# Will this change to a Trainium2 kernel pass its check?

The kernel runs 3 model parts in a row (falcon, hunyuan, whisper) on the 8 cores of one Trainium2 chip. It is written with Tile and Bass and kept as a source tree under src/, which a build step joins into one file. The check builds it, runs it in the instruction-level simulator with the race detector on, and compares the outputs with a reference. The source before the change passes.

## The change

~~~diff
--- a/src/common/layout.py
+++ b/src/common/layout.py
@@ -12,13 +12,13 @@
     h2=64 * KB,
     x2=80 * KB,
     mix_src=88 * KB,
-    x=92 * KB, xn=100 * KB, h=108 * KB, w_qkv=124 * KB, v=148 * KB, ka=153 * KB, qa=161 * KB, pt=169 * KB,
-    mix=181 * KB, junk=182 * KB,
+    x=92 * KB, xn=100 * KB, h=108 * KB, w_qkv=124 * KB, v=148 * KB, ka=153 * KB, qa=157 * KB, alibi=161 * KB,
+    p=171 * KB, pt=179 * KB, mix=187 * KB,
     w_up2=92 * KB, w_up3=108 * KB, w_down1=124 * KB, w_down2=140 * KB, recv=156 * KB, part=168 * KB,
     rest=181 * KB,
 )
 FALCON_KEPT = [(189 * KB, SHARED[0])]
-FALCON_BANKS = dict(acc=(0, 1), s0=(2,), s1=(3,), st=(4,), pv=(6, 7))
+FALCON_BANKS = dict(acc=(0, 1), s0=(2, 4), s1=(3, 5), t=(6,), pv=(7,), d0=(2,), d1=(3,))
 R4 = 0
 R0 = R4 + 24640
 R5 = R0 + 32768
--- a/src/falcon/attention.py
+++ b/src/falcon/attention.py
@@ -1,102 +1,86 @@
-from src.common.base import ALU, BF, F32, MASKED, P, block
+from src.common.base import ALU, ACTF, BF, F32, MASKED, P, block
 from src.common.evacuate import ACT, DVE, copy, shift
 from src.common.exchange import Move
-from src.common.ordering import no_order
-from src.common.planner import Later, act_us, mm_us
-from src.common.softmax import divide_by_sums, exp_shifted, row_max
+from src.common.planner import Later, act_us, dve_us, mm_us
+from src.common.softmax import divide_by_sums
 from src.common.tensor import chain, turn
 from src.common.topology import NEAR_ENGINES, other_die, same_die
 from src.falcon.config import DH, HC, NB
+from src.falcon.constants import REACH
 def plan_attention(k, j, mix_src):
     nc, tag = k.nc, f"att{j}"
     q, keys = block(j), (j + 1) * P
     op = lambda name, ways, deps, prio, **kw: k.op(f"{tag}.{name}", ways, deps, 10 + j + prio, scope=tag, **kw)
-    m8 = k.next("m8", [P, HC], F32, 2)
-    m8a = k.next("m8a", [P, HC], F32, 2)
-    maxed = []
-    for pair in range(2):
-        for lo in range(0, keys, 512):
-            n = min(512, keys - lo)
-            s = [Later(lambda e=e: k.acc(f"s{e}")) for e in range(2)]
-            def pe(pair=pair, lo=lo, n=n, s=s):
-                for e in range(2):
-                    nc.tensor.matmul(
-                        s[e].open()[:, :n], lhsT=k.qa[:, pair, e, q], rhs=k.ka[:, pair, e, lo : lo + n],
-                        start=True, stop=True,
-                    )
-            deps = [k.q_done[j]] + [k.k_done[b] for b in range(lo // P, (lo + n) // P)] + k.ready_alibi
-            sc = op(f"s{pair}.{lo}", {"pe": (mm_us(n, 2), pe)}, deps, 0.5, opens=("s0", "s1"))
-            last = lo + n == keys
-            for e in range(2):
-                h = 2 * pair + e
-                def dve(h=h, e=e, lo=lo, n=n, s=s, last=last):
-                    if not last:
-                        row_max(nc, m8a[:, h : h + 1], s[e][:, :n])
-                        return
-                    junk, writer = k.junk.pop(0)
-                    one = nc.vector.tensor_tensor_reduce(
-                        junk[:, :n], s[e][:, :n], k.mask_q[:, 512 - n :], scale=1.0,
-                        scalar=(m8a[:, h : h + 1] if lo else MASKED), op0=ALU.add, op1=ALU.max,
-                        accum_out=m8[:, h : h + 1],
-                    )
-                    if writer is not None:
-                        no_order(k.tc, one, writer, "junk is never read")
-                    k.junk.append((junk, one.ins.name))
-                d = op(f"max{h}.{lo}", {"dve": (0.1 + n / 960.0, dve)}, [sc], 0.1, closes=[(sc, f"s{e}")])
-                if last:
-                    maxed.append(d)
-    mc = k.m_cols[j % 2]
+    cuts = [(max(0, keys - 512), keys)] + ([(0, keys - 512)] if keys > 512 else [])
+    low = [k.next(f"low{n}", [P, HC], F32, 2) for n in range(len(cuts))]
+    bias = [low[0]] + [k.next("bias", [P, HC], F32, 2) for _ in cuts[1:]]
     small = Later(lambda: k.acc("pv", (P, 512), F32, name="small"))
-    def cols():
-        nc.vector.tensor_scalar(
-            mc[:].rearrange("p a (b c) -> p a b c", b=2)[:, :, ::-1, 0], m8[:].rearrange("p (a b) -> p a b", a=2),
-            -1.0, None, ALU.mult,
-        )
     def small_bf(lo):
         return small.tile[:, lo : lo + P].bitcast(BF).rearrange("p (a b) -> p a b", a=2)
     def weighted():
         return small.tile[:, P : P + HC * (DH + 1)].rearrange("p (h e) -> p h e", h=HC)
-    def turn_max():
-        small.open()
-        for pair in range(2):
-            turn(nc, [(small_bf(0)[:, pair, :], mc[:, pair, :])], k.ident)
-    def put(engine):
-        for e, r in ((0, slice(64, 67)), (1, slice(0, 3))):
-            copy(nc, engine, k.qa[r, :, e, q], small_bf(0)[r])
-    a = op("cols", {"dve": (0.1, cols)}, maxed, 0.3)
-    b = op("turn_max", {"pe": (mm_us(P, 2), turn_max)}, [a], 0.1, opens="pv")
-    c = op("aux_q", {"dve": (0.55, lambda: put(DVE)), "act": (0.8, lambda: put(ACT))}, [b], 0.1)
-    pv_done = []
+    first, pv_done = None, []
     for pair in range(2):
-        pts = Later(lambda: k.next("pt", [P, 2, NB, P], BF, 3))
-        exps = []
-        for b0 in range(0, j + 1, 4):
-            nb = min(4, j + 1 - b0)
-            st = Later(lambda: k.acc("st", (P, 2, 4, P)))
-            def pe(pair=pair, b0=b0, nb=nb, st=st):
-                t = st.open()
+        heads, found, tiles = slice(2 * pair, 2 * pair + 2), [], []
+        for n, (lo, hi) in enumerate(cuts):
+            s, width = [Later(lambda e=e: k.acc(f"s{e}")) for e in range(2)], hi - lo
+            def pe(pair=pair, lo=lo, hi=hi, s=s):
                 for e in range(2):
-                    for i in range(nb):
-                        b = b0 + i
-                        nc.tensor.matmul(
-                            t[:, e, i, :], lhsT=k.ka[:, pair, e, block(b)], rhs=k.qa[:, pair, e, q],
-                            start=True, stop=(b < j),
-                        )
-                        if b == j:
-                            nc.tensor.matmul(t[:, e, i, :], lhsT=k.ident[:], rhs=k.mask_t[:], start=False, stop=True)
-            def act(b0=b0, nb=nb, st=st, pts=pts):
-                t = pts.tile if b0 else pts.open()
-                exp_shifted(nc, t[:, :, b0 : b0 + nb, :], st[:, :, :nb, :], 0.125)
-            cost = mm_us(P, 2 * nb + (2 if b0 + nb > j else 0))
-            sc = op(f"st{pair}.{b0}", {"pe": (cost, pe)}, [c], 0.2, opens="st")
-            exps.append(op(f"exp{pair}.{b0}", {"act": (act_us(2 * nb * P), act)}, [sc], 0.2, closes=[sc]))
+                    rows = slice(64 * e, 64 * e + 64)
+                    nc.tensor.matmul(
+                        s[e].open()[:, : hi - lo], lhsT=k.qa[rows, pair, q], rhs=k.ka[rows, pair, lo:hi],
+                        start=True, stop=True,
+                    )
+            ready = [k.q_done[j], *(k.k_done[b] for b in range(lo // P, hi // P)), *k.ready_alibi, k.scored]
+            sc = k.scored = op(f"s{pair}.{lo}", {"pe": (mm_us(width), pe)}, ready, 0.5, opens=("s0", "s1"))
+            tiles.append((sc, s))
+            end = REACH if n == 0 else 512
+            def least(e, n=n, pair=pair, s=s, table=slice(end - width, end)):
+                h, at = 2 * pair + e, s[e][:, : table.stop - table.start]
+                nc.vector.tensor_tensor_reduce(
+                    at, at, k.alibi[:, h, table], scale=1.0, scalar=-MASKED, op0=ALU.add, op1=ALU.min,
+                    accum_out=low[n][:, h : h + 1],
+                )
+            for e in range(2):
+                dve = lambda e=e, least=least: least(e)
+                found.append(op(f"low{2 * pair + e}.{lo}", {"dve": (0.1 + width / 960.0, dve)}, [sc], 0.1))
+        if len(cuts) > 1:
+            def both(heads=heads):
+                far = k.apart[:, heads]
+                nc.vector.tensor_tensor(low[1][:, heads], low[1][:, heads], far, ALU.add)
+                nc.vector.tensor_tensor(low[0][:, heads], low[0][:, heads], low[1][:, heads], ALU.min)
+                nc.vector.tensor_tensor(bias[1][:, heads], low[0][:, heads], far, ALU.subtract)
+            found = [op(f"both{pair}", {"dve": (0.2, both)}, found, 0.1)]
+        for e in range(2):
+            h, p = 2 * pair + e, Later(lambda: k.next("p", [P, NB * P], BF, 4))
+            exps = []
+            for n, (lo, hi) in enumerate(cuts):
+                def act(n=n, lo=lo, hi=hi, e=e, h=h, p=p, s=tiles[n][1]):
+                    nc.scalar.activation(p.opened()[:, lo:hi], s[e][:, : hi - lo], ACTF.Exp, bias=bias[n][:, h : h + 1], scale=-1.0)
+                free = k.p_read[-4:-3]
+                ready = found if len(cuts) > 1 else [found[e]]
+                exps.append(op(f"exp{h}.{lo}", {"act": (act_us(hi - lo), act)}, [*ready, *free], 0.2, closes=[(tiles[n][0], f"s{e}")]))
             k.last_exp = exps[-1]
-        def weigh(pair=pair, pts=pts):
-            for h in (2 * pair, 2 * pair + 1):
-                e, o = h % 2, weighted()
-                chain(nc, o[:, h, :], [(pts[:, e, b, :], k.v[:, b, h, :]) for b in range(j + 1)])
-        us, values = mm_us(DH + 1, 2 * (j + 1)), [k.v_done[b] for b in range(j + 1)]
-        pv_done.append(op(f"pv{pair}", {"pe": (us, weigh)}, [*exps, *values], 0.0))
+            t = Later(lambda: k.acc("t", (P, NB, P), BF, name="turned"))
+            def turn_p(p=p, t=t):
+                return turn(nc, [(t.opened()[:, b, :], p[:, block(b)]) for b in range(j + 1)], k.ident)
+            a = op(f"turn{h}", {"pe": (mm_us(P, j + 1), turn_p)}, exps, 0.2, opens="t")
+            k.p_read.append(a)
+            pt = Later(lambda: k.next("pt", [P, NB, P], BF, 4))
+            out = lambda engine, pt=pt, t=t: copy(nc, engine, pt.open()[:, : j + 1, :], t[:, : j + 1, :])
+            ways = {
+                "dve": (0.08 + dve_us(keys, 2), lambda out=out: out(DVE)), "act": (act_us(keys), lambda out=out: out(ACT)),
+            }
+            b = op(f"turned{h}", ways, [a, *k.pt_read[-4:-3]], 0.1, closes=[a])
+            def weigh(h=h, pt=pt):
+                small.opened()
+                return chain(nc, weighted()[:, h, :], [(pt[:, n, :], k.v[:, n, h, :]) for n in range(j + 1)])
+            opens = None if first else "pv"
+            us, values = mm_us(DH + 1, j + 1), [k.v_done[n] for n in range(j + 1)]
+            c = op(f"pv{h}", {"pe": (us, weigh)}, [b, *values, first], 0.0, opens=opens)
+            first = first or c
+            k.pt_read.append(c)
+            pv_done.append(c)
     mix = k.next("mix", [P, HC, DH], BF, 2)
     def divide():
         divide_by_sums(nc, mix[:], weighted(), k.next("rec", [P, HC], F32, 2)[:])
@@ -108,7 +92,7 @@
             shift(nc, engine, mix_src[:, j % 2, f, :], small_bf(0)[:, f, :], k.vec("b_v", f))
     d = op("divide", {"dve": (0.75, divide)}, pv_done, 0.0)
     e = op("turn_mix", {"pe": (mm_us(P, 2), turn_mix)}, [d], 0.0)
-    return op("mix", {"act": (0.6, lambda: out(ACT)), "dve": (0.5, lambda: out(DVE))}, [e], 0.0, closes=[b])
+    return op("mix", {"act": (0.6, lambda: out(ACT)), "dve": (0.5, lambda: out(DVE))}, [e], 0.0, closes=[first])
 def plan_exchange_mix(k, s, mix_src, deps):
     def plan(rank):
         place = lambda to: k.mix_in[s][:, rank ^ to, :, :]
--- a/src/falcon/constants.py
+++ b/src/falcon/constants.py
@@ -1,11 +1,9 @@
 from concourse import bass
-import numpy as np
-from src.common.base import ACTF, ALU, BF, F32, P
-from src.common.constants import causal_mask
+from src.common.base import ALU, BF, F32, MASKED, P
 from src.common.evacuate import DVE, copy
 from src.common.planner import Later, mm_us
 from src.common.stream import Load
-from src.common.tensor import chain, warm
+from src.common.tensor import warm
 from src.common.vectors import Stack, on_all_partitions
 from src.falcon.config import HC, KD, T
 def plan_constants(k):
@@ -14,8 +12,8 @@
         k.consts.make_identity()
         k.consts.minus_half(nc.gpsimd)
     def warm_up(count):
-        junk = k.acc("st", (P, 2, 4, P), name="warm_up")
-        warm(nc, count, [junk[:, n % 2, n // 2, :] for n in range(8)], k.ident)
+        junk = k.acc("t", (P, 4, P), name="warm_up")
+        warm(nc, count, [junk[:, n, :] for n in range(4)], k.ident)
     k.keep_warm = lambda name, count, after, prio: op(
         name, {"pe": (mm_us(P, count), lambda: warm_up(count))}, [k.ready_ident, *after], prio
     )
@@ -58,64 +56,41 @@
     c = k.op("cols_" + names[0], {"dve": (0.2, lambda: copy(nc, DVE, out[:], turned[:]))}, [t], prio, closes=[t])
     for name in names:
         k.ready_vec[name] = c
-def plan_zero_scores(k):
-    nc, op = k.nc, k.op
-    k.ka = k.at("ka", [P, 2, 2, T], BF, "ka")
-    k.qa = k.at("qa", [P, 2, 2, T], BF, "qa")
-    def zero_ka(n):
-        return lambda: nc.gpsimd.memset(k.ka[:, n // 4, n // 2 % 2, n % 2 * T // 2 : (n % 2 + 1) * T // 2], 0.0)
-    def zero_qa(pair):
-        src = k.ident[:].unsqueeze(1).broadcast_to((P, 2 * T // P, P))
-        dst = k.qa[:, pair, :, :].rearrange("p e (a b) -> p (e a) b", b=P)
-        return lambda: nc.scalar.activation(dst, src, ACTF.Copy, scale=0.0)
-    piece = lambda n, deps: op(f"zero_ka{n}", {"pool": (0.46, zero_ka(n))}, [k.ready_ident, *deps], prio=0.7)
-    k.zeroed = [piece(n, []) for n in range(4)]
-    k.zeroed += [op(f"zero_qa{n}", {"act": (1.9, zero_qa(n))}, [k.ready_ident], prio=0.1) for n in range(2)]
-    k.zero_rest = lambda after: k.zeroed.extend(piece(n, [after]) for n in range(4, 8))
+def plan_scaled_vector(k, name, of, width, factor, prio):
+    out = k.keep(name, [P, width])
+    tile, at = k.vectors[of]
+    emit = lambda: k.nc.vector.tensor_scalar(out[:], tile[:, at : at + width], factor, None, ALU.mult)
+    k.vectors[name] = (out, 0)
+    k.ready_vec[name] = k.op(name, {"dve": (0.1, emit)}, [k.ready_vec[of]], prio)
+REACH = 640
+def plan_scores(k):
+    k.ka = k.at("ka", [P, 2, T], BF, "ka")
+    k.qa = k.at("qa", [P, 2, T], BF, "qa")
+    k.scored, k.p_read, k.pt_read = None, [], []
 def plan_alibi(k, after):
     nc, op = k.nc, k.op
-    k.mask_t = k.keep("mask_t", [P, P], BF)
-    k.mask_q = k.keep("mask_q", [P, 512], BF)
-    slope = k.keep("slope", [P, HC], BF)
-    k.m_cols = [k.keep(f"m_cols{n}", [P, 2, P], BF) for n in range(2)]
-    rows = np.zeros((3, T), np.float32)
-    rows[0] = 1.0
-    rows[1] = np.arange(T) // P * P
-    rows[2] = np.arange(T) % P
-    const = nc.inline_tensor(rows, name="alibi_rows")
-    def key_rows():
-        rows = ((0, slice(64, 67)), (1, slice(0, 3)))
-        parts = [(k.ka[r, pair, e, :], const[:, :]) for pair in range(2) for e, r in rows]
-        k.stream.plain(Load(k.ka, parts, nc.gpsimd))
-    def mask_t():
-        nc.gpsimd.memset(k.mask_t[:], 0.0)
-        causal_mask(nc, k.mask_t[:], keys_on_partitions=True)
-    def mask_q():
-        nc.gpsimd.memset(k.mask_q[:], 0.0)
-        causal_mask(nc, k.mask_q[:, 3 * P :])
-    def columns():
-        for mc in k.m_cols:
-            nc.vector.memset(mc[:], 0.0)
-            for at in (1, 2):
-                dst = mc[:].rearrange("p a (b c) -> p a b c", b=2)[:, :, ::-1, at]
-                nc.vector.tensor_scalar(dst, slope[:].rearrange("p (a b) -> p a b", a=2), 8.0, None, ALU.mult)
-    consts = Later(lambda: k.acc("acc", (P, 2), F32, name="aux_c"))
-    def turn():
-        t = consts.open()
-        for pair in range(2):
-            chain(nc, t[:, pair : pair + 1], [(k.m_cols[0][:, pair, :], k.ident[:, 0:1])])
-    col = k.keep("aux_c_sb", [P, 2])
-    def fill(pair, e):
-        r = (slice(64, 67), slice(0, 3))[e]
-        row = k.qa[r, pair, e, :]
-        return lambda: nc.vector.tensor_scalar(row, row, col[r, pair : pair + 1], None, ALU.add)
+    slope, minus = k.keep("slope", [P, HC], BF), k.keep("minus_slope", [P, HC])
+    k.alibi = k.at("alibi", [P, HC, REACH], F32)
+    k.apart = k.keep("apart", [P, HC])
+    def count():
+        nc.gpsimd.iota(k.alibi[:, 0, :], pattern=[[1, REACH]], base=-512, channel_multiplier=0, allow_small_or_imprecise_dtypes=True)
+    def slopes():
+        nc.vector.tensor_scalar(minus[:], slope[:], -1.0, None, ALU.mult)
+        nc.vector.tensor_scalar(k.apart[:], slope[:], 384.0, None, ALU.mult)
+    def scale(h):
+        return lambda: nc.gpsimd.tensor_scalar(k.alibi[:, h, :], k.alibi[:, 0, :], minus[:, h : h + 1], None, ALU.mult)
+    def mask():
+        own = k.alibi[:, :, 512:]
+        nc.gpsimd.affine_select(
+            out=own, in_=own, compare_op=ALU.is_ge, fill=-MASKED, base=0, pattern=[[0, HC], [-1, P]], channel_multiplier=1
+        )
     load = lambda: k.stream.plain(on_all_partitions(k, slope, ["slope"], HC), queue=nc.gpsimd)
     sl = op("slope", {"pool": (1.0, load)}, [k.ready_ident], prio=0.6, lag=3.0)
-    kr = op("key_rows", {"pool": (2.4, key_rows)}, [*k.zeroed, after], prio=2, lag=3.0)
-    ma = [op(f.__name__, {"pool": (1.6, f)}, [after], prio=2) for f in (mask_t, mask_q)]
-    co = op("m_cols", {"dve": (0.85, columns)}, [sl, after], prio=3)
-    tu = op("turn_aux_c", {"pe": (0.2, turn)}, [co, k.ready_ident], prio=3, opens="acc")
-    cc = op("aux_c", {"dve": (0.1, lambda: copy(nc, DVE, col[:], consts[:]))}, [tu], prio=3, closes=[tu])
-    fi = [op(f"fill_qa{p}{e}", {"dve": (0.5, fill(p, e))}, [cc, *k.zeroed], prio=3) for p in range(2) for e in range(2)]
-    k.ready_alibi = [kr, *ma, *fi]
+    c = op("alibi_count", {"pool": (1.4, count)}, [k.ready_ident, after], prio=2)
+    m = op("minus_slope", {"dve": (0.2, slopes)}, [sl, after], prio=3)
+    last = c
+    for h in (3, 2, 1, 0):
+        last = op(f"alibi{h}", {"pool": (1.1, scale(h))}, [m, last], prio=2)
+    masked = op("alibi_mask", {"pool": (0.8, mask)}, [last], prio=2)
+    k.ready_alibi = [masked]
 
--- a/src/falcon/down.py
+++ b/src/falcon/down.py
@@ -57,9 +57,9 @@
     rest = k.at("rest", [P, DC], F32, f"rest{s}", plus=s * 2 * KB)
     add = lambda: nc.vector.tensor_tensor(rest[:], k.x2[s][:], k.b_down[:], ALU.add)
     k.down_base[s] = got = k.ops(tag)(f"{tag}.base", {"dve": (0.6, add)}, [k.hid_ready[s][0]], 50 + s)
-    for i, bank in ((1, "acc"), (2, "s0"), (3, "acc")):
+    for i, bank in ((1, "acc"), (2, "d0"), (3, "acc")):
         k.added[s] = got = _plan_for_peer(k, s, i, bank, rest, [got])
-    return _plan_own(k, s, "s1", rest, [got])
+    return _plan_own(k, s, "d1", rest, [got])
 def make_outbuf(k):
     k.outbuf = [Rows(k.at("outbuf", [P, 8, DC], BF, f"outbuf{s}", plus=8 * s * KB)) for s in range(NS)]
     k.own = [k.at("own", [P, DC], BF, f"own{s}", plus=s * KB) for s in range(NS - 1)] + [k.outbuf[NS - 1][:, 0, :]]
--- a/src/falcon/ln1.py
+++ b/src/falcon/ln1.py
@@ -5,7 +5,7 @@
 from src.common.planner import Later, act_us, mm_us
 from src.common.stream import Load
 from src.falcon.config import D, EPS, KD
-from src.falcon.constants import plan_alibi, plan_vectors
+from src.falcon.constants import plan_alibi, plan_scaled_vector, plan_vectors
 from src.falcon.qkv import plan_kq, plan_loads_qkv, plan_v
 def plan_rstd(k, name, stats, after, prio):
     nc = k.nc
@@ -106,12 +106,12 @@
         return k.turned
     at = normalize(0, (("s0", "dve"), ("s1", "act")))
     k.keep_warm("warm_k", 8, [k.turned], 19.9)
-    k.zero_rest(k.x_done[0])
     plan_vectors(k, ("b_k", "b_q", "b_v"), 0.5, 0.9, k.ready_ident, at[KD - 1])
+    plan_scaled_vector(k, "nb_q", "b_q", 2, -0.125, 0.9)
     turned = normalize_share("q", 4, k.h_mid, 0.6, at[0], 11.0)
     plan_alibi(k, after=turned)
     project(0, at, after=k.keep_warm("warm_q", 16, [turned], 0.6))
-    at = normalize(1, (("pv", "dve"), ("pv", "act")), after=turned)
+    at = normalize(1, (("t", "dve"), ("pv", "act")), after=turned)
     project(1, at)
     normalize_share("h", 8, k.h_in, 2.5, at[0], 15.0)
     for n in (1, 2, 3):
--- a/src/falcon/plan.py
+++ b/src/falcon/plan.py
@@ -5,7 +5,7 @@
 from src.common.topology import arms
 from src.falcon.attention import plan_attention, plan_exchange_mix
 from src.falcon.config import DC, KD, NB, NS
-from src.falcon.constants import plan_constants, plan_zero_scores
+from src.falcon.constants import plan_constants, plan_scores
 from src.falcon.down import make_outbuf, plan_down, plan_gather, plan_load_w_down, plan_store, store_ops
 from src.falcon.ln1 import plan_ln1_qkv
 from src.falcon.oproj import plan_ln2, plan_loads_o, plan_o_proj
@@ -21,10 +21,9 @@
     k.stats2 = [RowStats(k.st2[s][:], k.keep(f"ln2_sums{s}", [P, 3])) for s in range(NS)]
     k.exchange.open(Block([k.h_mid, k.h_in, *k.mix_in, *k.h2, *k.st2], 21))
     plan_constants(k)
-    plan_zero_scores(k)
+    plan_scores(k)
     plan_ln1_qkv(k)
     plan_loads_o(k)
-    k.junk = [(k.at("junk", [P, 512], BF, f"junk{n}", plus=n * KB), None) for n in range(2)]
     mix_src = [k.at("mix_src", [P, 2, 2, P], BF, f"mix_src{s}", plus=s * KB) for s in range(NS)]
     mixed = [plan_attention(k, j, mix_src[j // 2]) for j in range(NB)]
     sent = [plan_exchange_mix(k, s, mix_src[s], mixed[2 * s : 2 * s + 2]) for s in range(NS)]
--- a/src/falcon/qkv.py
+++ b/src/falcon/qkv.py
@@ -1,5 +1,5 @@
 from src.common.base import BF, P, block
-from src.common.evacuate import ACT, DVE, copy, shift
+from src.common.evacuate import ACT, DVE, copy, scale_shift
 from src.common.layout import KB
 from src.common.planner import Later, act_us, dve_us, mm_us
 from src.common.weights import Weight, rows_along
@@ -19,7 +19,7 @@
     k.op("v_ones", {"dve": (0.1, lambda: nc.vector.memset(k.v[:, :, :, DH], 1.0))}, prio=0)
 def plan_kq(k, n, name, rhs, cols, deps, prio, after=None):
     nc = k.nc
-    bias, dst = {"w_k": ("b_k", k.ka), "w_q": ("b_q", k.qa)}[name]
+    bias, dst, factor = {"w_k": ("b_k", k.ka, 1.0), "w_q": ("nb_q", k.qa, -0.125)}[name]
     size = cols.stop - cols.start
     acc = Later(lambda: k.acc("acc", (P, 2, 256), name="kq"))
     step = 4 if size > P else 8
@@ -32,18 +32,17 @@
     parts = [part(f, lo) for f in range(2) for lo in range(0, KD, step)]
     first, last = k.plan.accumulate("acc", parts, prio, after, f"qkv{n}")
     k.last_pe = last
-    halves = [(e, slice(64 * e, 64 * e + 64)) for e in range(2)]
     def out(name, fs, deps, closes=()):
         def run(engine):
-            outs = [(dst[r, f, e, cols], acc[r, f, :size], k.vec(bias, f)[r]) for f in fs for e, r in halves]
-            return [shift(nc, engine, *one) for one in outs][-1]
+            outs = [(dst[:, f, cols], acc[:, f, :size], factor, k.vec(bias, f)) for f in fs]
+            return [scale_shift(nc, engine, *one) for one in outs][-1]
         ways = {
-            "act": (2 * len(fs) * act_us(size, True), lambda: run(ACT)),
-            "dve": (2 * len(fs) * (0.15 + dve_us(size)), lambda: run(DVE)),
+            "act": (len(fs) * act_us(size, True), lambda: run(ACT)),
+            "dve": (len(fs) * (0.15 + dve_us(size)), lambda: run(DVE)),
         }
         if n < 2:
             del ways["dve"]
-        return k.op(name, ways, [*deps, k.ready_vec[bias], *k.zeroed], 9, closes=closes, scope=f"qkv{n}")
+        return k.op(name, ways, [*deps, k.ready_vec[bias]], 9, closes=closes, scope=f"qkv{n}")
     if n < 2:
         half = out(f"{name[2]}{n}.out0", (0,), [last])
         return out(f"{name[2]}{n}.out1", (1,), [last, half], [first])
--- a/src/hunyuan/ahead.py
+++ b/src/hunyuan/ahead.py
@@ -154,7 +154,7 @@
     ready = op("alloc", {"dve": (1.4, alloc)}, [f.down_pe[3, 3]], 4, scope="h_alloc")
     out = {}
     for tt in range(NT):
-        tag, where = f"qkv{tt}", ("s0", "s1")[tt % 2]
+        tag, where = f"qkv{tt}", ("d0", "d1")[tt % 2]
         at = lambda what, engine, us, emit, deps, prio, tag=tag, **kw: op(
             f"h_{tag}.{what}", {engine: (us, emit)}, deps, prio, scope="h_" + tag, **kw)
         qk, vv = Later(lambda: f.acc("acc", (128, 2, SL), name="qk")), Later(lambda w=where: f.acc(w, (128, SL), name="vv"))
~~~

## Review

Nothing has been printed yet beyond the change itself, which moves SBUF offsets and PSUM banks in src/common/layout.py and rewrites attention. Which lines of src/ use the bank names, the function acc, the helpers opened and scale_shift that the change relies on, and zeroed, which it removes?

~~~text
$ grep -rnE 'BANKS|def acc|def opened|def open\b|scale_shift|zeroed|zero_rest|k\.junk|def (at|keep|next)\(|"(st|s0|s1|pv|d0|d1|t)"|closes=|opens=' src
src/hunyuan/attention.py:54:        a = op(name, {"pe": (mm_us(384), pe)}, ready, 56 + n, opens=("tp", "m"), scope=name)
src/hunyuan/attention.py:56:        return op(name + ".dve", {"dve": (0.5, most)}, [a], 6 + n, closes=[(a, "tp"), (a, "m")], scope=name)
src/hunyuan/attention.py:60:        b = op(tag + ".pe", {"pe": (mm_us(128, 3), lambda: turn_least(k, unit(n), row.open()))}, [a], 40, opens="tp", scope=tag)
src/hunyuan/attention.py:61:        return op(tag + ".put", {"act": (0.47, lambda: put_least(k, unit(n), row))}, [b], 2, closes=[b], scope=tag)
src/hunyuan/attention.py:63:        st, tag = Later(lambda: k.bank("e", [128, 2, 512], F32, name="st")), f"h_exp{n}{pair}"
src/hunyuan/attention.py:64:        a = op(tag, {"pe": (mm_us(384, 2), lambda: scores_turned(k, unit(n), pair, st.open()))}, ready, 45 + n, opens="e", scope=tag)
src/hunyuan/attention.py:65:        return op(tag + ".act", {"act": (act_us(768), lambda: exp_of(k, unit(n), pair, st))}, [a], 5, closes=[a], scope=tag)
src/hunyuan/attention.py:67:        pv, tag, last = Later(lambda: k.bank("tp", [128, 3, E + 1], F32, name="pv")), f"h_pv{n}", None
src/hunyuan/attention.py:71:            last = op(f"{tag}.{i}", {"pe": (0.28, pe)}, [*exps, last], 45.5 + n, opens=None if first else "tp", scope=tag)
src/hunyuan/attention.py:73:        return op(tag + ".div", {"dve": (0.65, lambda: divide(k, unit(n), pv))}, [last], 3, closes=[first], scope=tag)
src/hunyuan/attention.py:83:                rearrange="R (S j) t f -> S (t j) R f", sizes={"j": 16, "t": 3})
src/hunyuan/ahead.py:85:            first = op(f"{tag}.{n}", {pe: (us, emit)}, deps, 52.5 + 0.1 * t0, opens="tp", scope="h_" + tag)
src/hunyuan/ahead.py:86:            done = op(f"{tag}.{n}.out", {engine: (us_out, out)}, [first], 4, closes=[first], scope="h_" + tag)
src/hunyuan/ahead.py:108:    a = op("h_late", {pe: (us, emit)}, [loaded], 63, opens="tp", scope="h_late")
src/hunyuan/ahead.py:109:    b = op("h_late.out", {dve: (us_out, out)}, [a], 8, closes=[a], scope="h_late")
src/hunyuan/ahead.py:119:        a = at(f"turn{g}", "pe", 0.55, lambda g=g, tp=tp: text_turn(k, g, tp.open()), [loaded, memory], 59, opens="tp")
src/hunyuan/ahead.py:120:        turned.append(at(f"turned{g}", "dve", 0.65, lambda g=g, tp=tp: text_turned(k, g, tp), [a], 5, closes=[a]))
src/hunyuan/ahead.py:125:        a = at(f"kv{i}", "pe", 1.45, lambda i=i, kv=kv: text_kv(k, i, kv.open()), turned, 59, opens="tp")
src/hunyuan/ahead.py:126:        b = at(f"bias{i}", "dve", 0.6, lambda i=i, kv=kv: text_bias(k, i, kv), [a], 5, closes=[a])
src/hunyuan/ahead.py:130:    a = at("gain", "pe", 0.3, lambda: text_gain(k, tq.open()), normed, 59, opens="tp")
src/hunyuan/ahead.py:131:    return at("gained", "act", 0.75, lambda: text_gained(k, tq), [a], 5, closes=[a])
src/hunyuan/ahead.py:157:        tag, where = f"qkv{tt}", ("s0", "s1")[tt % 2]
src/hunyuan/ahead.py:176:                   opens=None if first else ("acc", where))
src/hunyuan/ahead.py:178:        b = at("bias", "dve", 0.85, bias_out, [a, bias], 4, closes=[(first, "acc"), (first, where)])
src/hunyuan/ahead.py:181:        e = at("turn", "pe", 0.3, lambda tq=tq, cell=cell: qk_turn(k, cell["zn"], tq.open()), [d], 52, opens="tp")
src/hunyuan/ahead.py:182:        out[tt] = at("out", "act", 0.8, lambda tt=tt, tq=tq: qk_out(k, tt, tq), [e], 3, closes=[e])
src/hunyuan/context.py:3:from src.common.layout import EARLY, HUNYUAN, HUNYUAN_BANKS, HUNYUAN_KEPT
src/hunyuan/context.py:7:        memory = Memory(program.arena, HUNYUAN, HUNYUAN_KEPT, HUNYUAN_BANKS, early=EARLY)
src/whisper/context.py:4:from src.common.layout import WHISPER, WHISPER_BANKS, WHISPER_EARLY, WHISPER_KEPT
src/whisper/context.py:10:        memory = Memory(program.arena, WHISPER, WHISPER_KEPT, WHISPER_BANKS, early=WHISPER_EARLY)
src/common/evacuate.py:9:def scale_shift(nc, engine, out, in_, scale, bias):
src/common/arena.py:33:    def next(self):
src/common/arena.py:41:    def next(self):
src/common/arena.py:50:    def at(self, key, shape, dtype, name=None, plus=0):
src/common/arena.py:52:    def keep(self, name, shape, dtype, frame=None):
src/common/tensor.py:5:def accumulate(nc, slots):
src/common/layout.py:21:FALCON_BANKS = dict(acc=(0, 1), s0=(2,), s1=(3,), st=(4,), pv=(6, 7))
src/common/layout.py:44:HUNYUAN_BANKS = dict(
src/common/layout.py:63:WHISPER_BANKS = dict(
src/common/exchange.py:32:    def open(self, block):
(96 lines in all)
~~~

The grep printed FALCON_BANKS and the definition of scale_shift; those of acc and opened were not printed. What does src/common/layout.py say about the offsets of every named SBUF region?

~~~text
$ cat -n src/common/layout.py | sed -n '1,70p'
1	KB = 1024
2	END = 207 * KB + 512
3	SHARED = (209920, END)
4	FALCON = dict(
5	    w_up0=0, w_up1=16 * KB,
6	    x_late=0,
7	    h_in=16 * KB,
8	    w_o=32 * KB,
9	    mix_in=48 * KB,
10	    outbuf=32 * KB,
11	    own=76 * KB,
12	    h2=64 * KB,
13	    x2=80 * KB,
14	    mix_src=88 * KB,
15	    x=92 * KB, xn=100 * KB, h=108 * KB, w_qkv=124 * KB, v=148 * KB, ka=153 * KB, qa=161 * KB, pt=169 * KB,
16	    mix=181 * KB, junk=182 * KB,
17	    w_up2=92 * KB, w_up3=108 * KB, w_down1=124 * KB, w_down2=140 * KB, recv=156 * KB, part=168 * KB,
18	    rest=181 * KB,
19	)
20	FALCON_KEPT = [(189 * KB, SHARED[0])]
21	FALCON_BANKS = dict(acc=(0, 1), s0=(2,), s1=(3,), st=(4,), pv=(6, 7))
22	R4 = 0
23	R0 = R4 + 24640
24	R5 = R0 + 32768
25	E1 = R5 + 13824
26	R2 = E1 + 21440
27	R1 = R2 + 34144
28	R3 = R1 + 30976
29	E2 = R3 + 16896
30	E3 = E2 + 23904
31	HUNYUAN = dict(
32	    wmodA=156 * KB, wmodB=167 * KB, cond=180 * KB, silt=180 * KB + 352, sil=180 * KB + 384, part66=180 * KB + 416,
33	    bm01r=R2 + 11264, wqkv=R2 + 16896, bqkvr=R2 + 28512, hrows=R2 + 29920,
34	    bqkv=R2 - 1056, sq=R2 - 1568, ss=R2 - 1184, hT=R2, zn=R2 + 30048, z=R3 + 5632,
35	    w_o=R1, w_cq=R0, w_co=R2, qT=R4, kT=R4 + 3072, V=R4 + 6144, pt=R4 + 8288, mix=R4 + 22112,
36	    memx=R3, wckv=R5 + 8192,
37	    p=R4, cpt=R4 + 4096, mix2=R4 + 7168, mix2T=R4 + 9984, q2=R4 + 12096, x2b=R4 + 13632, csq=R4 + 15744,
38	    qc=R5, cT=R5 + 3072, x2rows=R5 + 5184, rall=R5 + 8000, x2tok=R5 + 11072, cAll=R3,
39	    w_up=R1, part=R1 + 16896, w_down=R0, gate=R0 + 16896, hid=R0 + 22528,
40	    t4=R4, o=R4 + 5632, xb=R4 + 7168, u3=R4 + 17856, recv0=R1 + 25344, outg0=R1 + 28160, recv=R2, outg=R2 + 16896,
41	)
42	EARLY = [(E1, R2 - 1568), (E2, E3)]
43	HUNYUAN_KEPT = [(E3, SHARED[0])]
44	HUNYUAN_BANKS = dict(
45	    condT=(5,), modps=(6, 7), b01ps=(5,), bqkvps=(6,), turnh=(4,),
46	    tp=(4, 5, 6, 7),
47	    e=(0, 2),
48	    xot=(1, 2), mxt=(3,), acc=(0, 1, 2),
49	    cacc=(0, 1), cs=(3, 4, 7, 3, 0, 1, 4, 7), css=(2,), ctp=(5,), cpv=(6,), m2t=(2,), coacc=(0, 1, 7),
50	    mean=(3,), var=(4,), gps=(6, 7, 6), bps=(5,), xps=(6, 7),
51	    up=(0, 1, 2, 3, 4, 5), dn=(6, 7, 6, 0, 1, 2) + (0, 1) * 6,
52	)
53	WHISPER = dict(
54	    mem0=R1 + 16896, mem1=R1 + 19456, mem2=R1 + 22016,
55	    memT=R1, w_up=R0, w_down=R2, w_coO=R0 + 22528, w_coC=R0 + 25088,
56	)
57	WHISPER_EARLY = [(E1, R2), (E2, E3), (R4 + 9280, R4 + 17856)]
58	WHISPER_BESIDE = [(R3, E2), (R1 + 7680, R1 + 16896), (R5, R5 + 11072), (R4 + 17856, R0), (R0 + 31744, R5),
59	                  (R0 + 16896, R0 + 22528), (R2 + 16896, R2 + 19712)]
60	WHISPER_BEHIND = [(R1 + 16896, R1 + 25344), (R0 + 26368, R0 + 31744), (R0 + 12800, R0 + 16896), (R4, R4 + 9280),
61	                  (R2 + 12800, R2 + 16896), (R2 + 19712, R1)]
62	WHISPER_KEPT = WHISPER_BESIDE + WHISPER_BEHIND
63	WHISPER_BANKS = dict(
64	    lnA=(5,), hT=(7, 5), b_qkv=(2,), xres=(3,), qk=(6,), v=(7,),
65	    qkT=(5,), qkcT=(7,), s=(6, 5, 7), sPT=(6,), smix=(5,),
66	    ahead=(2, 0, 1), memT=(0, 1), kv=(2, 3, 4), kv_late=(6, 7),
67	    x=(5, 6), gram=(7,),
68	    cqrows=(0,), cqgb=(5,), cq=(7,), cqT=(7,), cqcT=(5,),
69	    cs=(0, 3), PT=(0, 3, 1, 4), norm=(0,), co=(2,), coc=(5,),
70	    upgb=(4,), x2t=(7,), up=(0, 1, 2, 3, 4), dn=(7, 5, 0), ln3=(6,), red=(4,),
~~~

src/common/layout.py printed offsets by key; with the change rest at 181 KB, recv at 156 KB and part at 168 KB share bytes with qa, alibi, p and pt, and s0 gains bank 4 while d0 and d1 reuse banks 2 and 3. First hazards: shared bytes and shared banks. How does the arena hand out tiles through at and next, and does it order reuse?

~~~text
$ cat -n src/common/arena.py | sed -n '1,80p'
1	from src.common.base import bytes_of
2	from src.common.layout import END
3	BANK = 2048
4	class Arena:
5	    def __init__(self, tc, stack):
6	        self.sbuf = stack.enter_context(tc.sbuf_pool(name="arena", bufs=1))
7	        self.psum = stack.enter_context(tc.psum_pool(name="banks", bufs=1))
8	        self.serial = 0
9	    def _name(self, name):
10	        self.serial += 1
11	        return f"{name}_{self.serial}"
12	    def tile(self, name, shape, dtype, offset):
13	        assert offset + bytes_of(shape, dtype) <= END, (name, shape, offset)
14	        return self.sbuf.tile(list(shape), dtype, name=self._name(name), offset=offset)
15	    def bank(self, name, shape, dtype, bank):
16	        return self.psum.tile(list(shape), dtype, name=self._name(name), offset=BANK * bank)
17	class Frame:
18	    def __init__(self, arena, spans):
19	        self.arena, self.spans = arena, [list(span) for span in spans]
20	    def take(self, size):
21	        for span in self.spans:
22	            if span[0] + size <= span[1]:
23	                span[0] += size
24	                return span[0] - size
25	        raise MemoryError(f"{size} bytes, left: {self.spans}")
26	    def tile(self, name, shape, dtype):
27	        return self.arena.tile(name, shape, dtype, self.take(bytes_of(shape, dtype)))
28	class Ring:
29	    def __init__(self, arena, name, shape, dtype, offset=0, n=1, banks=None):
30	        self.arena, self.name, self.shape, self.dtype = arena, name, shape, dtype
31	        self.offset, self.banks, self.turn = offset, banks, 0
32	        self.n = n if banks is None else len(banks)
33	    def next(self):
34	        k, self.turn = self.turn % self.n, self.turn + 1
35	        if self.banks is not None:
36	            return self.arena.bank(self.name, self.shape, self.dtype, self.banks[k])
37	        return self.arena.tile(self.name, self.shape, self.dtype, self.offset + k * bytes_of(self.shape, self.dtype))
38	class Turns:
39	    def __init__(self, tiles):
40	        self.tiles, self.turn = tiles, 0
41	    def next(self):
42	        self.turn += 1
43	        return self.tiles[(self.turn - 1) % len(self.tiles)]
44	class Memory:
45	    def __init__(self, arena, places, kept, banks, **frames):
46	        self.arena, self.places, self.banks = arena, places, banks
47	        self.kept = Frame(arena, kept)
48	        self.frames = {name: Frame(arena, spans) for name, spans in frames.items()}
49	        self.taken = dict.fromkeys(banks, 0)
50	    def at(self, key, shape, dtype, name=None, plus=0):
51	        return self.arena.tile(name or key, shape, dtype, self.places[key] + plus)
52	    def keep(self, name, shape, dtype, frame=None):
53	        return self.frame(frame).tile(name, shape, dtype)
54	    def frame(self, name):
55	        return self.kept if name is None else self.frames[name]
56	    def ring(self, key, shape, dtype, n=1, frame=None):
57	        if key in self.banks:
58	            return Ring(self.arena, key, shape, dtype, banks=self.banks[key])
59	        if key in self.places:
60	            return Ring(self.arena, key, shape, dtype, self.places[key], n)
61	        return Ring(self.arena, key, shape, dtype, self.frame(frame).take(n * bytes_of(shape, dtype)), n)
62	    def bank(self, key, shape, dtype, at=None, name=None):
63	        if at is None:
64	            banks = self.banks[key]
65	            at = banks[self.taken[key] % len(banks)]
66	            self.taken[key] += 1
67	        return self.arena.bank(name or key, shape, dtype, at)
~~~

The grep located the closes and opens uses but was cut at 40 of 96 lines, so the helpers of the planner are still unseen. What does src/common/planner.py do with opens, closes, Later, opened and with dependencies between ops?

~~~text
$ cat -n src/common/planner.py | sed -n '1,80p'
1	from src.common.ordering import under, wait_for
2	def mm_us(n, count=1):
3	    return count * max(n / 1950.0 + 0.0005, 0.026)
4	def act_us(n, scaled=False):
5	    return (0.27 if scaled else 0.18) + n / 1200.0
6	def dve_us(n, rate=1):
7	    return 0.07 + n / (960.0 * rate)
8	SEM_US = 0.12
9	class Op:
10	    __slots__ = ("name", "ways", "deps", "prio", "opens", "closes", "lag", "end", "seq", "engine", "last", "pace")
11	    def __init__(self, name, ways, deps, prio, opens, closes, lag, seq, pace):
12	        self.name, self.ways, self.prio, self.lag = name, ways, prio, lag
13	        self.opens = (opens,) if isinstance(opens, str) else opens or ()
14	        self.closes = [c if isinstance(c, tuple) else (c, c.opens[0]) for c in closes]
15	        self.deps = [d for d in (*deps, pace) if d is not None]
16	        self.seq, self.end, self.engine, self.last, self.pace = seq, None, None, None, pace
17	class Later:
18	    def __init__(self, make):
19	        self.make, self.tile = make, None
20	    def open(self):
21	        self.tile = self.make()
22	        return self.tile
23	    def opened(self):
24	        return self.open() if self.tile is None else self.tile
25	    def __getitem__(self, key):
26	        return self.tile[key]
27	class Planner:
28	    def __init__(self, tc, exchange, banks):
29	        self.tc, self.nc, self.exchange, self.ops = tc, tc.nc, exchange, []
30	        self.clock = {"sp": 0.9}
31	        self.slots, self.turn, self.log = {}, {}, []
32	        for tag, n in banks.items():
33	            self.add_banks(tag, n)
34	    def add_banks(self, tag, n):
35	        self.slots[tag], self.turn[tag] = [0.0] * n, 0
36	    def op(self, name, ways, deps=(), prio=0, opens=None, closes=(), lag=SEM_US, pace=None, scope=None):
37	        if scope:
38	            ways = {engine: (us, under(self.nc, scope, emit)) for engine, (us, emit) in ways.items()}
39	        one = Op(name, ways, deps, prio, opens, list(closes), lag, len(self.ops), pace)
40	        self.ops.append(one)
41	        return one
42	    def accumulate(self, tag, steps, prio, after=None, scope=None):
43	        first = prev = None
44	        for name, us, emit, deps in steps:
45	            opens = tag if first is None else None
46	            prev = self.op(name, {"pe": (us, emit)}, [prev or after, *deps], prio, opens=opens, scope=scope)
47	            first = first or prev
48	        return first, prev
49	    def load(self, name, mbytes, emit, deps=(), prio=0, pace=None):
50	        return self.op(name, {"sp": (mbytes / 0.29, emit)}, deps, prio, lag=2.3, pace=pace)
51	    def send(self, name, emit, deps, prio, lag):
52	        return self.op(name, {"pool": (0.5, emit)}, deps, prio, lag=lag, scope=name)
53	    def settle(self, name, group, sent, us, prio):
54	        a = self.op(name + ".wait", {name: (us, lambda: None)}, [sent], lag=0.0)
55	        return self.op(name, {"pool": (0.1, lambda: self.exchange.settle(group))}, [a], prio, scope=name)
56	    def _start(self, o, eng):
57	        ready = 0.0
58	        for d in o.deps:
59	            ready = max(ready, d.end + (d.lag if d.engine != eng else 0.0))
60	        for tag in o.opens:
61	            slot = self.slots[tag][self.turn[tag]]
62	            if slot is None:
63	                return None
64	            ready = max(ready, slot)
65	        return max(ready, self.clock.get(eng, 0.0))
66	    def _pick(self, avail):
67	        first, able = {}, {}
68	        for o in avail:
69	            found = [(s + cost, s, eng) for eng, (cost, _) in o.ways.items() if (s := self._start(o, eng)) is not None]
70	            if found:
71	                _, start, eng = min(found)
72	                able.setdefault(eng, []).append((start, o))
73	                first[eng] = min(first.get(eng, start), start)
74	        assert able, "planner: every available op waits for a PSUM bank, such as " + avail[0].name
75	        eng = min(first, key=first.get)
76	        start, o = min(
77	            ((start, o) for start, o in able[eng] if start <= first[eng] + 0.02), key=lambda so: (so[1].prio, so[1].seq)
78	        )
79	        return o, eng, start
80	    def run(self):
~~~

Arena places every PSUM tile by bank with no guard of its own, and _start of the planner knows slots by tag, so d0 and s0 are independent there. Also warm_up takes t without opens. Next hazard: in ln1, can normalize(1) hold t while warm_q runs?

~~~text
$ cat -n src/falcon/ln1.py | sed -n '48,125p'
48	        half, prev = per // 2, None
49	        us = {"act": act_us(P, True), "dve": 0.27}[engine]
50	        for first in (lo, lo + half):
51	            prev = op(
52	                f"evac{tag}.{first}",
53	                {engine: (half * us, lambda out_of=out_of, first=first: out_of(first))},
54	                [t, k.ready_vec[gains[0]], prev], prio, closes=[t] if first > lo else (),
55	            )
56	            for d in range(first, first + half):
57	                out[d] = prev
58	    return out
59	def plan_ln1_qkv(k):
60	    nc = k.nc
61	    k.k_done, k.q_done, k.v_done, k.x_done = {}, {}, {}, {}
62	    x, loaded = {}, {}
63	    def load_local(b, parts, prio):
64	        x[b] = k.at("x", [P, D], BF, f"x{b}", plus=b * 4 * KB)
65	        ops = []
66	        for i in range(parts):
67	            def emit(c=slice(i * D // parts, (i + 1) * D // parts)):
68	                load = Load(x[b][:], [(x[b][:, c], k.ins["x"][block(b), c])])
69	                return k.stream.plain(load) if parts > 1 else k.stream.section(f"x{b}", [[load]])
70	            ops.append(k.load(f"x{b}.{i}", 0.5 / parts, emit, prio=prio))
71	        loaded[b] = [ops[i * parts // 4] for i in range(4)]
72	    def load_shared(tag, plus, first, per, queue):
73	        x[tag] = k.at("x_late", [P, D], BF, f"x{tag}", plus=plus)
74	        def emit():
75	            row = (k.core.on(queue) // per + first) * P
76	            k.stream.section(f"x{tag}", [[Load(x[tag][:], [(x[tag][:], k.ins["x"][bass.ds(row, P), :])], queue)]])
77	        return emit
78	    load_local(0, 2, 0.1)
79	    plan_loads_qkv(k)
80	    emit = load_shared("q", 0, 2, 4, nc.scalar)
81	    loaded["q"] = [k.op("xq", {"act": (0.5, emit)}, [k.ready_pid_act], -0.5, lag=4.5)] * 4
82	    load_local(1, 1, 0.2)
83	    loaded["h"] = [k.load("xh", 0.5, load_shared("h", 4 * KB, 4, 2, nc.sync), prio=0.5)] * 4
84	    h0 = k.at("h", [P, 2, KD, P], BF, "h0")
85	    share, k.x_read = {}, []
86	    def normalize(b, ways, after=None):
87	        xn, normed = plan_ln1_block(k, b, x[b], loaded[b], b, after=after)
88	        k.x_done[b] = normed
89	        return plan_turn(k, b, xn, normed, lambda d: h0[:, b, d, :], ("g_a", "b_a"), b + 0.5, ways)
90	    def project(b, at, after=None):
91	        cols, src = block(b), lambda d: h0[:, b, d, :]
92	        k.k_done[b] = plan_kq(k, b, "w_k", src, cols, at, 20 + b)
93	        k.q_done[b] = plan_kq(k, b, "w_q", src, cols, at, 20 + b, after)
94	        if b == 0:
95	            after = k.keep_warm("warm_v", 16, [k.last_pe], 20.4)
96	        k.v_done[b] = plan_v(k, b, src, at, 20.5 + b, after, bank=f"s{b}")
97	    def normalize_share(tag, n, into, prio, after, lag):
98	        xn, normed = plan_ln1_block(k, tag, x[tag], loaded[tag], prio, chunks=n, after=after)
99	        own = k.at("x_late", [P, n, P], BF, "own_" + tag, plus={"q": 8, "h": 10}[tag] * KB)
100	        gains = ("g_a" + tag, "b_a" + tag)
101	        at = plan_turn(k, tag, xn, normed, lambda d: own[:, d, :], gains, prio, (("s0", "act"),))
102	        def send():
103	            k.exchange.broadcast(into[:], own[:].rearrange("p d t -> p (d t)"), tag, repeat="R p f -> S p R f")
104	        share[tag] = k.send(f"send_{tag}", send, list(set(at.values())), prio, lag)
105	        k.x_read.append(k.settle(f"settle_{tag}", tag, share[tag], 22.0, 8.5))
106	        return k.turned
107	    at = normalize(0, (("s0", "dve"), ("s1", "act")))
108	    k.keep_warm("warm_k", 8, [k.turned], 19.9)
109	    k.zero_rest(k.x_done[0])
110	    plan_vectors(k, ("b_k", "b_q", "b_v"), 0.5, 0.9, k.ready_ident, at[KD - 1])
111	    turned = normalize_share("q", 4, k.h_mid, 0.6, at[0], 11.0)
112	    plan_alibi(k, after=turned)
113	    project(0, at, after=k.keep_warm("warm_q", 16, [turned], 0.6))
114	    at = normalize(1, (("pv", "dve"), ("pv", "act")), after=turned)
115	    project(1, at)
116	    normalize_share("h", 8, k.h_in, 2.5, at[0], 15.0)
117	    for n in (1, 2, 3):
118	        sent = share["q" if n == 1 else "h"]
119	        at = {d: sent for d in range(KD)}
120	        if n == 1:
121	            src = k.h_mid[:].rearrange("p (b h) (d t) -> p b h d t", b=2, t=P)
122	        else:
123	            src = k.h_in[:, 4 * n - 8 : 4 * n - 4, :].rearrange("p (b h) (d t) -> p b h d t", b=2, t=P)
124	        per = 4 if n == 1 else 8
125	        rhs = lambda d, src=src, per=per: src[:, :, d // per, d % per, :]
~~~

The planner's run method starts at line 80, and its body was not printed. How does it record slots on open and close, in what order does it emit, and what does it do for closes of a slot that another tag shares by bank?

~~~text
$ cat -n src/common/planner.py | sed -n '80,140p'
80	    def run(self):
81	        waits, users, avail, held = {}, {}, [], {}
82	        for o in self.ops:
83	            pending = [d for d in o.deps if d.end is None]
84	            for d in pending:
85	                users.setdefault(d, []).append(o)
86	            if pending:
87	                waits[o] = len(pending)
88	            else:
89	                avail.append(o)
90	        self.ops = []
91	        while avail:
92	            o, eng, start = self._pick(avail)
93	            avail.remove(o)
94	            for tag in o.opens:
95	                turn = self.turn[tag]
96	                held[o, tag], self.slots[tag][turn] = turn, None
97	                self.turn[tag] = (turn + 1) % len(self.slots[tag])
98	            cost, emit = o.ways[eng]
99	            o.engine, o.end = eng, start + cost
100	            self.clock[eng] = o.end
101	            self.log.append((start, o.end, eng, o.name))
102	            o.last = emit()
103	            if o.pace:
104	                wait_for(self.tc, o.last, o.pace.last, "pacing")
105	            for opener, tag in o.closes:
106	                assert (opener, tag) in held, f"planner: {o.name} closes {opener.name}, which holds no bank"
107	                self.slots[tag][held.pop((opener, tag))] = o.end + SEM_US
108	            for u in users.get(o, ()):
109	                waits[u] -= 1
110	                if not waits[u]:
111	                    del waits[u]
112	                    avail.append(u)
113	        assert not waits, "planner: unreachable ops, such as " + next(iter(waits)).name
114	def in_order(words, jobs):
115	    for word in words.split():
116	        jobs[word[0]](*map(int, word[1:]))
117	class Background:
118	    def __init__(self, stream, units, clash, mark):
119	        self.stream, self.units, self.clash, self.mark = stream, units, clash, mark
120	        self.evacuate, self.pending = None, ""
121	        self.loads = []
122	    def run(self, names, load=True):
123	        for name in names.split():
124	            assert not self.clash(self.pending, name), (self.pending, name)
125	            with self.stream.nc.named_scope("bg_" + name):
126	                after = self.units.pop(name)()
127	            self.settle()
128	            self.evacuate, self.pending = after, name
129	            if self.loads and load:
130	                self.stream.behind([self.loads.pop(0)], self.mark())
131	    def settle(self):
132	        if self.evacuate:
133	            self.evacuate()
134	        self.evacuate, self.pending = None, ""
~~~

Whether all users of the banks by tag are known is open because the first grep was cut. Which lines of src/falcon use the acc function, opens or bank tags, and where are st, pv, s0 and s1 still named?

~~~text
$ grep -rnE 'acc\(|opens=|add_banks|zeroed|zero_rest|keep_warm|"(st|s0|s1|pv)"|MASKED' src/falcon
src/falcon/down.py:24:    acc = Later(lambda: k.acc(bank, (P, DC), name="down"))
src/falcon/down.py:40:    acc = Later(lambda: k.acc(bank, (P, DC), name="down"))
src/falcon/down.py:46:    k.down_pe[s, i] = a = op(name, {"pe": (mm_us(DC, KF), section)}, [*k.hid_ready[s], *k.ready_down[i]], 50 + s, opens=bank)
src/falcon/down.py:60:    for i, bank in ((1, "acc"), (2, "s0"), (3, "acc")):
src/falcon/down.py:62:    return _plan_own(k, s, "s1", rest, [got])
src/falcon/constants.py:17:        junk = k.acc("st", (P, 2, 4, P), name="warm_up")
src/falcon/constants.py:19:    k.keep_warm = lambda name, count, after, prio: op(
src/falcon/constants.py:55:    turned = Later(lambda: k.acc("s1", (P, rows.height), BF, name="cols_t"))
src/falcon/constants.py:57:    t = k.op("turn_" + names[0], {"pe": (0.2, turn)}, [*loads, k.ready_ident, turn_after], prio, opens="s1")
src/falcon/constants.py:72:    k.zeroed = [piece(n, []) for n in range(4)]
src/falcon/constants.py:73:    k.zeroed += [op(f"zero_qa{n}", {"act": (1.9, zero_qa(n))}, [k.ready_ident], prio=0.1) for n in range(2)]
src/falcon/constants.py:74:    k.zero_rest = lambda after: k.zeroed.extend(piece(n, [after]) for n in range(4, 8))
src/falcon/constants.py:102:    consts = Later(lambda: k.acc("acc", (P, 2), F32, name="aux_c"))
src/falcon/constants.py:114:    kr = op("key_rows", {"pool": (2.4, key_rows)}, [*k.zeroed, after], prio=2, lag=3.0)
src/falcon/constants.py:117:    tu = op("turn_aux_c", {"pe": (0.2, turn)}, [co, k.ready_ident], prio=3, opens="acc")
src/falcon/constants.py:119:    fi = [op(f"fill_qa{p}{e}", {"dve": (0.5, fill(p, e))}, [cc, *k.zeroed], prio=3) for p in range(2) for e in range(2)]
src/falcon/up.py:24:        acc = Later(lambda: k.acc("acc", (P, 4, P), name="up"))
src/falcon/attention.py:1:from src.common.base import ALU, BF, F32, MASKED, P, block
src/falcon/attention.py:20:            s = [Later(lambda e=e: k.acc(f"s{e}")) for e in range(2)]
src/falcon/attention.py:28:            sc = op(f"s{pair}.{lo}", {"pe": (mm_us(n, 2), pe)}, deps, 0.5, opens=("s0", "s1"))
src/falcon/attention.py:39:                        scalar=(m8a[:, h : h + 1] if lo else MASKED), op0=ALU.add, op1=ALU.max,
src/falcon/attention.py:49:    small = Later(lambda: k.acc("pv", (P, 512), F32, name="small"))
src/falcon/attention.py:67:    b = op("turn_max", {"pe": (mm_us(P, 2), turn_max)}, [a], 0.1, opens="pv")
src/falcon/attention.py:75:            st = Later(lambda: k.acc("st", (P, 2, 4, P)))
src/falcon/attention.py:91:            sc = op(f"st{pair}.{b0}", {"pe": (cost, pe)}, [c], 0.2, opens="st")
src/falcon/context.py:12:    def acc(self, tag, shape=(P, 512), dtype=F32, name=None):
src/falcon/qkv.py:24:    acc = Later(lambda: k.acc("acc", (P, 2, 256), name="kq"))
src/falcon/qkv.py:46:        return k.op(name, ways, [*deps, k.ready_vec[bias], *k.zeroed], 9, closes=closes, scope=f"qkv{n}")
src/falcon/qkv.py:53:    acc = Later(lambda: k.acc(bank, (P, FC), name="v_acc"))
src/falcon/ln1.py:37:        tile = Later(lambda bank=bank: k.acc(bank, (P, per, P), BF, name="ln1_t"))
src/falcon/ln1.py:45:            opens=bank,
src/falcon/ln1.py:95:            after = k.keep_warm("warm_v", 16, [k.last_pe], 20.4)
src/falcon/ln1.py:101:        at = plan_turn(k, tag, xn, normed, lambda d: own[:, d, :], gains, prio, (("s0", "act"),))
src/falcon/ln1.py:107:    at = normalize(0, (("s0", "dve"), ("s1", "act")))
src/falcon/ln1.py:108:    k.keep_warm("warm_k", 8, [k.turned], 19.9)
src/falcon/ln1.py:109:    k.zero_rest(k.x_done[0])
src/falcon/ln1.py:113:    project(0, at, after=k.keep_warm("warm_q", 16, [turned], 0.6))
src/falcon/ln1.py:114:    at = normalize(1, (("pv", "dve"), ("pv", "act")), after=turned)
src/falcon/oproj.py:45:    where = "acc" if s < NS - 1 else "s0"
src/falcon/oproj.py:46:    acc = Later(lambda: k.acc(where, (P, DC), name="o"))
(42 lines in all)
~~~

Printed run pairs opens and closes by opening op and tag, not by bank, and warm_up has no opens, so no slot of the planner stops warm_q or warm_v from writing bank 6 between a normalize(1) turn on t and its evac. When can that turn start, from plan_ln1_block and plan_turn costs and dependencies?

~~~text
$ cat -n src/falcon/ln1.py | sed -n '1,58p'
1	from concourse import bass
2	from src.common.base import BF, F32, P, block
3	from src.common.layout import KB
4	from src.common.norms import RowStats, gain_out, turn_chunks
5	from src.common.planner import Later, act_us, mm_us
6	from src.common.stream import Load
7	from src.falcon.config import D, EPS, KD
8	from src.falcon.constants import plan_alibi, plan_vectors
9	from src.falcon.qkv import plan_kq, plan_loads_qkv, plan_v
10	def plan_rstd(k, name, stats, after, prio):
11	    nc = k.nc
12	    a = k.op(name + "_ve", {"dve": (0.1, lambda: stats.add_eps(nc, EPS))}, [after], prio)
13	    power = lambda: stats.rstd_by_pool(nc, k.consts.minus_half(nc.gpsimd))
14	    return k.op(name, {"pool": (0.6, power)}, [a, k.ready_ident], prio)
15	def plan_ln1_block(k, tag, x, loaded, prio, chunks=KD, after=None):
16	    nc, op = k.nc, k.ops(f"ln1_{tag}")
17	    stats = RowStats.on(k.next("ln1_st", [P, 27], F32, 2), 4)
18	    key, plus = {0: ("xn", 0), 1: ("xn", 4 * KB), "q": ("x_late", 12 * KB), "h": ("x_late", 14 * KB)}[tag]
19	    xn = k.at(key, [P, P, chunks], BF, f"xn_{tag}", plus=plus)
20	    def add(i):
21	        return lambda: stats.add(nc, i, x[:, i * 512 : (i + 1) * 512])
22	    done = [op(f"stats{tag}.{i}", {"dve": (0.6, add(i))}, [loaded[i], after], prio) for i in range(4)]
23	    ag = op(f"aggr{tag}", {"dve": (0.27, lambda: stats.combine(nc))}, done, prio)
24	    ready = plan_rstd(k, f"rs{tag}", stats, ag, prio)
25	    def norm():
26	        src = x[:].rearrange("p (a b) -> p a b", b=KD)
27	        if chunks < KD:
28	            src = src[:, :, bass.ds((k.core.on(nc.vector) % (KD // chunks)) * chunks, chunks)]
29	        stats.normalize(nc, xn[:], src)
30	    cost = 0.75 if chunks == KD else 0.07 + chunks * P / 2000.0
31	    return xn, op(f"norm{tag}", {"dve": (cost, norm)}, [ready], prio)
32	def plan_turn(k, tag, xn, normed, dst, gains, prio, ways):
33	    nc, op, out, chunks = k.nc, k.ops(f"ln1_{tag}"), {}, xn.shape[-1]
34	    per = min(8, chunks)
35	    for n, (bank, engine) in enumerate(ways):
36	        lo = n * per
37	        tile = Later(lambda bank=bank: k.acc(bank, (P, per, P), BF, name="ln1_t"))
38	        def pe(lo=lo, tile=tile):
39	            turn_chunks(nc, tile.open(), range(lo, lo + per), lambda d: [xn[:, :, d]], k.ident)
40	        def out_of(first, lo=lo, tile=tile, engine=engine):
41	            gain, bias = (lambda d, name=name: k.vec(name, d) for name in gains)
42	            return gain_out(nc, engine, tile, range(first, first + half), dst, gain, bias, lo)
43	        t = op(
44	            f"turn{tag}.{lo}", {"pe": (mm_us(P, per), pe)}, [normed, k.ready_ident], prio,
45	            opens=bank,
46	        )
47	        k.turned = t
48	        half, prev = per // 2, None
49	        us = {"act": act_us(P, True), "dve": 0.27}[engine]
50	        for first in (lo, lo + half):
51	            prev = op(
52	                f"evac{tag}.{first}",
53	                {engine: (half * us, lambda out_of=out_of, first=first: out_of(first))},
54	                [t, k.ready_vec[gains[0]], prev], prio, closes=[t] if first > lo else (),
55	            )
56	            for d in range(first, first + half):
57	                out[d] = prev
58	    return out
~~~

Open hazards: d0 and d1 against s0 and s1 (banks 2 and 3), recv at 156 KB and part at 168 KB against qa, alibi, p, and t against warm_v. Which lines of src/falcon set last_exp, last_pe, ready_down, hid_ready, recv, part, and the bank of plan_v?

~~~text
$ grep -rnE 'last_exp|last_pe|ready_down|hid_ready|"recv"|"part"|"rest"|plan_v\(|where|w_down[12]|w_up[23]|NS =|NB =|KD =|DC =|FC =|plan_[a-z_0-9]+\(k, s' src/falcon
src/falcon/down.py:15:    key = ("w_up1", "w_down1", "w_down2", "w_up0")[i]
src/falcon/down.py:18:    k.ready_down[i] = [k.load(f"w_down{i}.{part}", 0.5, plain(part), deps, prio=prio, pace=pace) for part in range(4)]
src/falcon/down.py:22:def _plan_own(k, s, bank, rest, waits):
src/falcon/down.py:27:        return f"{tag}.0.{f0}", mm_us(DC, 4), pe, [k.hid_ready[s][f0 // 4], k.ready_down[0][f0 // 4]]
src/falcon/down.py:37:def _plan_for_peer(k, s, i, bank, rest, waits):
src/falcon/down.py:41:    part = k.at("part", [P, DC], BF, f"part{s}_{i}", plus=(3 * s + i - 1) * DC * 2)
src/falcon/down.py:46:    k.down_pe[s, i] = a = op(name, {"pe": (mm_us(DC, KF), section)}, [*k.hid_ready[s], *k.ready_down[i]], 50 + s, opens=bank)
src/falcon/down.py:55:def plan_down(k, s):
src/falcon/down.py:57:    rest = k.at("rest", [P, DC], F32, f"rest{s}", plus=s * 2 * KB)
src/falcon/down.py:59:    k.down_base[s] = got = k.ops(tag)(f"{tag}.base", {"dve": (0.6, add)}, [k.hid_ready[s][0]], 50 + s)
src/falcon/down.py:61:        k.added[s] = got = _plan_for_peer(k, s, i, bank, rest, [got])
src/falcon/down.py:62:    return _plan_own(k, s, "s1", rest, [got])
src/falcon/down.py:66:def plan_gather(k, s, ready):
src/falcon/down.py:78:def plan_store(k, s):
src/falcon/config.py:4:NB = T // P
src/falcon/config.py:5:KD = D // P
src/falcon/config.py:6:NS = 4
src/falcon/config.py:8:FC = HC * DH
src/falcon/config.py:9:DC = D // 4
src/falcon/config.py:10:FFC = FF // 4
src/falcon/plan.py:14:    k.w_up, k.ready_up, k.w_down, k.ready_down = {}, {}, {}, {}
src/falcon/plan.py:15:    k.hid, k.hid_ready, k.up_read = {}, {}, {}
src/falcon/plan.py:30:    sent = [plan_exchange_mix(k, s, mix_src[s], mixed[2 * s : 2 * s + 2]) for s in range(NS)]
src/falcon/plan.py:31:    stats = [plan_o_proj(k, s, sent[s]) for s in range(NS)]
src/falcon/plan.py:32:    k.h2_in = [plan_ln2(k, s, stats[s]) for s in range(NS)]
src/falcon/plan.py:39:        after = [k.last_exp]
src/falcon/plan.py:42:        plan_up(k, s, [k.h2_in[s], k.o_done[2]], after)
src/falcon/plan.py:43:    plan_load_w_down(k, 2, mixed, 1.7, pace=k.hid_ready[1][1])
src/falcon/plan.py:44:    plan_load_w_down(k, 1, qkv(6), 1.8, pace=k.hid_ready[2][1])
src/falcon/plan.py:52:    k.recv = [k.at("recv", [P, 3, DC], BF, f"recv{s}", plus=s * 3 * KB) for s in range(NS)]
src/falcon/plan.py:58:        k.finished = plan_down(k, s)
src/falcon/plan.py:60:            plan_gather(k, s, k.finished)
src/falcon/plan.py:61:            plan_store(k, s)
src/falcon/up.py:16:def plan_up(k, s, arrived, after):
src/falcon/up.py:22:    k.hid[s], k.hid_ready[s], k.up_read[s] = hid, [], []
src/falcon/up.py:34:        k.hid_ready[s].append(
src/falcon/attention.py:93:            k.last_exp = exps[-1]
src/falcon/attention.py:112:def plan_exchange_mix(k, s, mix_src, deps):
src/falcon/qkv.py:34:    k.last_pe = last
src/falcon/qkv.py:51:def plan_v(k, b, lhs, deps, prio, after=None, bank="acc"):
(48 lines in all)
~~~

The printed dependencies put turn1.0 after stats1, aggr1, rs1 and norm1, which all follow turnq, and keep_warm has warm_q wait for turnq and ready_ident, so warm_q likely precedes it; warm_v stays open. For d0 on bank 2 against o_proj s0: which waits in src/falcon/plan.py stand before plan_up and plan_down?

~~~text
$ cat -n src/falcon/plan.py | sed -n '12,75p'
12	from src.falcon.up import plan_load_w_up, plan_up
13	def up_to_gelu(k, plan_more):
14	    k.w_up, k.ready_up, k.w_down, k.ready_down = {}, {}, {}, {}
15	    k.hid, k.hid_ready, k.up_read = {}, {}, {}
16	    k.h_mid = k.at("h", [P, 8, KD // 4 * P], BF, "h_mid", plus=8 * KB)
17	    k.h_in = k.at("h_in", [P, 8, KD // 2 * P], BF)
18	    k.mix_in = [k.at("mix_in", [P, 8, 2, P], BF, f"mix_in{s}", plus=s * 4 * KB) for s in range(NS)]
19	    k.h2 = [k.at("h2", [P, 4, 4, P], BF, f"h2_{s}", plus=s * 4 * KB) for s in range(NS)]
20	    k.st2 = [k.keep(f"st2_{s}", [P, 4, 6]) for s in range(NS)]
21	    k.stats2 = [RowStats(k.st2[s][:], k.keep(f"ln2_sums{s}", [P, 3])) for s in range(NS)]
22	    k.exchange.open(Block([k.h_mid, k.h_in, *k.mix_in, *k.h2, *k.st2], 21))
23	    plan_constants(k)
24	    plan_zero_scores(k)
25	    plan_ln1_qkv(k)
26	    plan_loads_o(k)
27	    k.junk = [(k.at("junk", [P, 512], BF, f"junk{n}", plus=n * KB), None) for n in range(2)]
28	    mix_src = [k.at("mix_src", [P, 2, 2, P], BF, f"mix_src{s}", plus=s * KB) for s in range(NS)]
29	    mixed = [plan_attention(k, j, mix_src[j // 2]) for j in range(NB)]
30	    sent = [plan_exchange_mix(k, s, mix_src[s], mixed[2 * s : 2 * s + 2]) for s in range(NS)]
31	    stats = [plan_o_proj(k, s, sent[s]) for s in range(NS)]
32	    k.h2_in = [plan_ln2(k, s, stats[s]) for s in range(NS)]
33	    qkv = lambda b: [k.k_done[b], k.q_done[b], k.v_done[b], k.v_done[b + 1]]
34	    plan_load_w_up(k, 0, k.x_read, 1.3, pace=k.k_done[4])
35	    plan_load_w_up(k, 2, [*k.x2_ready, k.x_done[1]], 1.4, pace=k.k_done[4])
36	    plan_load_w_up(k, 3, qkv(0) + qkv(2), 1.5, pace=k.k_done[4])
37	    plan_load_w_up(k, 1, qkv(4) + qkv(6), 1.6)
38	    for s in range(NS):
39	        after = [k.last_exp]
40	        if s:
41	            after.append(k.settle(f"settle_h2_{s - 1}", f"h2_{s - 1}", k.h2_in[s - 1], 8.0, 8.5))
42	        plan_up(k, s, [k.h2_in[s], k.o_done[2]], after)
43	    plan_load_w_down(k, 2, mixed, 1.7, pace=k.hid_ready[1][1])
44	    plan_load_w_down(k, 1, qkv(6), 1.8, pace=k.hid_ready[2][1])
45	    plan_load_w_down(k, 3, k.up_read[3][0:1], 1.9)
46	    plan_load_w_down(k, 0, k.up_read[3][1:2], 2.0)
47	    plan_more(mixed)
48	    k.plan.run()
49	def down_and_out(k, receive, plan_first, plan_ahead):
50	    k.exchange.close()
51	    make_outbuf(k)
52	    k.recv = [k.at("recv", [P, 3, DC], BF, f"recv{s}", plus=s * 3 * KB) for s in range(NS)]
53	    tiles = receive()
54	    k.exchange.open(Block([*k.recv, *k.outbuf[: NS - 1], *tiles], 3 * NS + NS + len(tiles)))
55	    loaded = k.load("guest", *plan_first(), [k.up_read[3][3]], prio=70)
56	    k.here, k.stored, k.down_base, k.down_pe, k.copied, k.added = {}, {}, {}, {}, {}, {}
57	    for s in range(NS):
58	        k.finished = plan_down(k, s)
59	        if s < NS - 1:
60	            plan_gather(k, s, k.finished)
61	            plan_store(k, s)
62	    plan_ahead(k, loaded)
63	    k.plan.run()
64	def store_last(k):
65	    with k.nc.named_scope("store3"):
66	        for _, rank in arms(k.tc, ENG.SP):
67	            if rank == 0:
68	                for store in store_ops(k, NS - 1):
69	                    store()
~~~

plan_o_proj takes s0 for the last stage and the planner does not join s0 with d0. Which lines of src/falcon/oproj.py open and close that tile, and which later ops (h2_in) wait for the close, so that d0 in plan_down comes after it?

~~~text
$ cat -n src/falcon/oproj.py | sed -n '28,105p'
28	    prev = None
29	    for s in range(NS):
30	        xs = k.at("x", [P, DC], BF, f"xs{s}", plus=s * KB)
31	        x2 = k.at("x2", [P, DC], F32, f"x2_{s}", plus=s * 2 * KB)
32	        def load(s=s, xs=xs):
33	            pid = k.core.on(nc.sync)
34	            g, c = pid // 4, pid % 4
35	            k.stream.plain(Load(xs, [(xs[:], k.ins["x"][bass.ds((g + 2 * s) * P, P), bass.ds(c * DC, DC)])]))
36	        def add(xs=xs, x2=x2):
37	            nc.vector.tensor_tensor(x2[:], xs[:], b_o[:], ALU.add)
38	        ld = k.load(f"xs{s}", 0.13, load, [k.x_done[0]], prio=1.1)
39	        prev = k.op(f"x2_{s}", {"dve": (0.6, add)}, [ld, bias, k.k_done[2]], 9)
40	        k.x2.append(x2)
41	        k.x2_ready.append(prev)
42	def plan_o_proj(k, s, arrived):
43	    nc, tag = k.nc, f"o{s}"
44	    op = k.ops(tag)
45	    where = "acc" if s < NS - 1 else "s0"
46	    acc = Later(lambda: k.acc(where, (P, DC), name="o"))
47	    def step(i):
48	        mix = lambda t: k.mix_in[s][:, i, t % 2, :]
49	        pe = lambda: k.w_o.moving(nc, acc.opened()[:], mix, ts=(2 * i, 2 * i + 1))
50	        return f"{tag}.{i}", mm_us(DC, 2), pe, [arrived, k.ready_w_o[i]]
51	    first, last = k.plan.accumulate(where, [step(i) for i in range(8)], 27 if s == 0 else 30 + s, scope=tag)
52	    k.o_done[s] = last
53	    def add():
54	        nc.vector.tensor_tensor(k.x2[s][:], acc[:], k.x2[s][:], ALU.add)
55	    def stats():
56	        k.stats2[s].add(nc, 0, k.x2[s][:])
57	    a = op(f"{tag}.add", {"dve": (0.7, add)}, [last, k.x2_ready[s]], 8, closes=[first])
58	    b = op(f"{tag}.stats", {"dve": (0.6, stats)}, [a], 8)
59	    def plan(rank):
60	        return [Move.of(NEAR_ENGINES, k.st2[s][:, 0, :], [(to, k.st2[s][:, i, :]) for i, to in die_peers(rank)])]
61	    send = lambda: k.exchange.deliver(plan, "late", [k.st2[s][:]])
62	    return k.send(f"send_st{s}", send, [b], 7, (10.0, 12.0, 13.0, 11.0)[s])
63	def plan_ln2(k, s, arrived):
64	    nc, tag = k.nc, f"ln2_{s}"
65	    op = k.ops(tag)
66	    ag = op(f"{tag}.aggr", {"dve": (0.27, lambda: k.stats2[s].combine(nc))}, [arrived], 7)
67	    ready = plan_rstd(k, f"{tag}.rs", k.stats2[s], ag, 7)
68	    xn = k.next("ln2_xn", [P, DC], BF, 2)
69	    def norm():
70	        k.stats2[s].normalize(nc, xn[:], k.x2[s][:])
71	    n = op(f"{tag}.norm", {"dve": (0.4, norm)}, [ready], 7)
72	    tp = Later(lambda: k.acc("s1", (P, 4, P), BF, name="ln2_t"))
73	    def turn_all():
74	        turn_chunks(nc, tp.open(), range(4), lambda i: [xn[:, block(i)]], k.ident)
75	    def out():
76	        gain, bias = lambda i: k.vec("g_m", i), lambda i: k.vec("b_m", i)
77	        return gain_out(nc, ACT, tp, range(4), lambda i: k.h2[s][:, 0, i, :], gain, bias)
78	    t = op(f"{tag}.turn", {"pe": (mm_us(P, 4), turn_all)}, [n], 7, opens="s1")
79	    e = op(f"{tag}.out", {"act": (1.5, out)}, [t, k.ready_vec["g_m"]], 7, closes=[t])
80	    def plan(rank):
81	        return [Move.of(ALL_ENGINES, k.h2[s][:, 0, :, :], [(to, k.h2[s][:, i, :, :]) for i, to in die_peers(rank)])]
82	    send = lambda: k.exchange.deliver(plan, f"h2_{s}", [k.h2[s][:]])
83	    return k.send(f"send_h2_{s}", send, [e], 7, (7.0, 9.0, 9.0, 9.0)[s])
~~~

src/falcon/plan.py runs the planner at line 48 for attention, o_proj, ln2 and up, and again at 63 for down, so d0 and d1 follow every s0 close. Line 47 adds plan_more(mixed), and ln2 on s1 may now take bank 5, which tp lists. When do the tp ops of src/hunyuan/ahead.py run?

~~~text
$ cat -n src/hunyuan/ahead.py | sed -n '66,145p'
66	    sent = send("send_mods", gather, [], 6, 8.0)
67	    table = lambda: k.nc.scalar.preload_act_table_set("natural_log_exp_and_others")
68	    op("h_table", {"act": (1.3, table)}, [f.hid_ready[3][3]], 8, scope="h_table")
69	    vectors = at_once("vectors", early_vector_steps(k), [loaded], 50.4)
70	    heads = at_once("heads", head_vector_steps(k), [vectors], 50.4)
71	    bias = at_once("bias", bias_steps(k), [heads], 50.4)
72	    finish = lambda: mod_finish(k, k.mods[:, :, 0:2 * KT], k.mod01[:], k.b01[:])
73	    mod = run("mod", [("dve", 0.7, finish)], [sent, vectors], 50.5)
74	    applied = []
75	    for tt in range(NT):
76	        stats = run(f"stats{tt}", stats_steps(k, tt), [f.here[tt // 2]], 51.0 + tt // 2)
77	        apply = lambda tt=tt: ln_apply(k, tt)
78	        applied.append(run(f"apply{tt}", [("dve", 0.6, apply)], [stats, *f.stored[tt // 2]], 51.1 + tt // 2))
79	    turned = {}
80	    for t0 in range(0, NT, 2):
81	        steps, deps, tag = turn_steps(k, t0, t0 + 1), [mod, *applied[t0:t0 + 2]], f"turn{t0}"
82	        turned[t0 // 2] = []
83	        for n in range(0, len(steps), 2):
84	            (pe, us, emit), (engine, us_out, out) = steps[n:n + 2]
85	            first = op(f"{tag}.{n}", {pe: (us, emit)}, deps, 52.5 + 0.1 * t0, opens="tp", scope="h_" + tag)
86	            done = op(f"{tag}.{n}.out", {engine: (us_out, out)}, [first], 4, closes=[first], scope="h_" + tag)
87	            turned[t0 // 2].append(done)
88	    heads_out = plan_qkv(k, f, op, turned, bias)
89	    settled = f.settle("settle_parts", "all", f.copied[3, 3], 9.0, 8.5)
90	    loads = plan_loads(k, f, turned[NT // 2 - 1], settled)
91	    gained = plan_text_kv(k, op, loads["text"], settled)
92	    opened = op("h_open", {"pool": (0.9, lambda: open_first(k, f.outbuf[3]))}, [f.finished, f.here[2], sent, settled], 4, scope="h_open")
93	    shared = send("h_share", lambda: text_share(k), [opened, gained], 4, 8.0)
94	    gathered = send("gather3", gather_last, [shared], 6, 8.0)
95	    def store():
96	        hold(k.nc.sync, k.Vall[:])
97	        store_last()
98	    op("h_store3", {"sp": (3.5, store)}, [gathered, loads["w_cq"]], 70)
99	    plan_late(k, op, loads["text"], sent)
100	    plan_attention(k, op, send, f.plan.add_banks, heads_out, opened)
101	def open_first(k, outbuf):
102	    k.Kall = k.keep("Kall", [128, 8, 2, M_TXT], BF, "early")
103	    k.Vall = k.keep("Vall", [128, 8, 2, 2, E + 1], BF, "early")
104	    k.mixg = [k.keep(f"mixg{hf}", [HALF, 8, SL], BF, "early") for hf in range(2)]
105	    k.exchange.open(Block([k.Kall, k.Vall, *k.mixg, outbuf], 6))
106	def plan_late(k, op, loaded, mods):
107	    (pe, us, emit), (dve, us_out, out) = late_vector_steps(k, "tp")
108	    a = op("h_late", {pe: (us, emit)}, [loaded], 63, opens="tp", scope="h_late")
109	    b = op("h_late.out", {dve: (us_out, out)}, [a], 8, closes=[a], scope="h_late")
110	    finish = lambda: mod_finish(k, k.mods[:, :, 2 * KT:], k.modT[:], k.vecT[:, 0:4 * KT])
111	    op("h_late.mods", {"dve": (0.6, finish)}, [b, mods], 8, scope="h_late")
112	def plan_text_kv(k, op, loaded, settled):
113	    at = lambda name, engine, us, emit, deps, prio, **kw: op(
114	        f"h_text.{name}", {engine: (us, emit)}, deps, prio, scope="h_text", **kw)
115	    memory = at("alloc", "dve", 0.1, lambda: alloc_text(k), [settled], 4)
116	    turned, normed = [], []
117	    for g in range(2):
118	        tp = Later(lambda: k.bank("tp", [128, 4, 256], BF, name="ttp"))
119	        a = at(f"turn{g}", "pe", 0.55, lambda g=g, tp=tp: text_turn(k, g, tp.open()), [loaded, memory], 59, opens="tp")
120	        turned.append(at(f"turned{g}", "dve", 0.65, lambda g=g, tp=tp: text_turned(k, g, tp), [a], 5, closes=[a]))
121	    for i in range(2):
122	        kv, cell = Later(lambda: k.bank("tp", [128, 2, SL], F32, name="kv")), {}
123	        def scale(i=i, cell=cell):
124	            cell["ss"] = rms_scale(k, k.kz[i][:])
125	        a = at(f"kv{i}", "pe", 1.45, lambda i=i, kv=kv: text_kv(k, i, kv.open()), turned, 59, opens="tp")
126	        b = at(f"bias{i}", "dve", 0.6, lambda i=i, kv=kv: text_bias(k, i, kv), [a], 5, closes=[a])
127	        c = at(f"rms{i}", "act", 0.9, scale, [b], 5)
128	        normed.append(at(f"norm{i}", "dve", 0.3, lambda i=i, cell=cell: rms_apply(k, k.kz[i][:], cell["ss"], k.kn[i][:]), [c], 5))
129	    tq = Later(lambda: k.bank("tp", [128, 2, 2, 128], BF, name="tkn"))
130	    a = at("gain", "pe", 0.3, lambda: text_gain(k, tq.open()), normed, 59, opens="tp")
131	    return at("gained", "act", 0.75, lambda: text_gained(k, tq), [a], 5, closes=[a])
132	def plan_loads(k, f, turned, settled):
133	    def w_o():
134	        k.wo = square(k, "w_o", lambda src: rows_along(src, KT))
135	        k.stream.section("w_o", [k.wo.loads()])
136	    def w_cq():
137	        k.wcq = halves(k, "w_cq", rows_apart)
138	        k.stream.section("w_cq", [k.wcq[0].loads()])
139	    def text():
140	        k.stream.section("text", [plan_text(k), plan_late_vectors(k)])
141	    last, ops = f.stored[2][1], {}
142	    for name, size, emit, free in (
143	        ("text", 4.0, text, [f.down_pe[3, 2]]), ("w_o", 4.0, w_o, []),
144	        ("own_rows", 0.3, lambda: load_own_rows(k, k.nc.sync), [settled]),
145	        ("w_cq", 2.0, w_cq, [*turned, f.down_pe[3, 0]]),
~~~

src/hunyuan/ahead.py lines 66 to 131 pair each printed tp open with a close. Of the inputs, f.here, f.stored and f.finished there, and f.down_pe at lines 143 and 145, come from down_and_out. Those lines did not show which banks plan_more(mixed) uses, nor a start time for warm_v. Both stay open. Does the check confirm that the changed kernel passes despite these two points?

## Verdict

1. The change scores each head once, exponentiates with queries on partitions, transposes p, and moves offsets and banks.
2. SBUF: by shape, with NB 8, ka, qa, alibi, p, pt and mix follow one another from 153 KB to 188 KB, below the kept area at 189 KB. recv, part and rest are used after src/falcon/plan.py line 48 has emitted all attention. The ordering of remote recv writes by exchange.open was not read.
3. Rings: p and pt have four slots; exp waits for the turn four heads back, and turned for the pv four heads back. Planner lines 106-107 free an s slot at the exp. Opening order within p is likely by head.
4. Values: the far cut is 384 keys off its table, and apart is 384 times slope; the signs of low, bias and scale -1.0 agree.
5. d0 and d1 reuse banks 2 and 3 unknown to the planner, but plan_down is emitted in the second run, line 63, after the o_proj and ln2 closes.
6. Open: warm_up takes t without opens. warm_q likely precedes turn1.0, which needs stats1 to norm1 after turnq; warm_v after q(0) may come close to it.
7. Open: ln2 on s1 may take bank 5 in the first run; HUNYUAN_BANKS lists condT on 5, and the body of plan_more was not read.
8. The warm_v risk weighs most; it likely does not fire.

Forecast: passes.

## The check

~~~text
tile_stack_falcon_hunyuan_whisper.py: 52 modules, 3599 lines
Relative error of output 0 in the simulator: 4.711e-03
Relative error of output 1 in the simulator: 5.466e-03
Relative error of output 2 in the simulator: 6.998e-03
1 passed
~~~

## What the pass rests on

The check passed with output errors 4.711e-03, 5.466e-03 and 6.998e-03, so neither open point, warm_v on t or bank 5, fired. For a break by early reuse of p or t, what does lib say about tiles placed by offset, their release, and conflicting reads?

~~~text
$ grep -rnE 'potentially conflicting|waiting for tile slot|offset: *int|def (sbuf_pool|psum_pool|tile_pool|tile|release)\(|overlap' lib/concourse
(library or docs, not printed)
~~~

The verdict output did not show which order the safety of attention rests on. Which lines of the changed src/falcon/attention.py hold the exp wait free, the four-slot p ring and the t claim?

~~~text
$ cat -n src/falcon/attention.py | sed -n '14,85p'
14	    cuts = [(max(0, keys - 512), keys)] + ([(0, keys - 512)] if keys > 512 else [])
15	    low = [k.next(f"low{n}", [P, HC], F32, 2) for n in range(len(cuts))]
16	    bias = [low[0]] + [k.next("bias", [P, HC], F32, 2) for _ in cuts[1:]]
17	    small = Later(lambda: k.acc("pv", (P, 512), F32, name="small"))
18	    def small_bf(lo):
19	        return small.tile[:, lo : lo + P].bitcast(BF).rearrange("p (a b) -> p a b", a=2)
20	    def weighted():
21	        return small.tile[:, P : P + HC * (DH + 1)].rearrange("p (h e) -> p h e", h=HC)
22	    first, pv_done = None, []
23	    for pair in range(2):
24	        heads, found, tiles = slice(2 * pair, 2 * pair + 2), [], []
25	        for n, (lo, hi) in enumerate(cuts):
26	            s, width = [Later(lambda e=e: k.acc(f"s{e}")) for e in range(2)], hi - lo
27	            def pe(pair=pair, lo=lo, hi=hi, s=s):
28	                for e in range(2):
29	                    rows = slice(64 * e, 64 * e + 64)
30	                    nc.tensor.matmul(
31	                        s[e].open()[:, : hi - lo], lhsT=k.qa[rows, pair, q], rhs=k.ka[rows, pair, lo:hi],
32	                        start=True, stop=True,
33	                    )
34	            ready = [k.q_done[j], *(k.k_done[b] for b in range(lo // P, hi // P)), *k.ready_alibi, k.scored]
35	            sc = k.scored = op(f"s{pair}.{lo}", {"pe": (mm_us(width), pe)}, ready, 0.5, opens=("s0", "s1"))
36	            tiles.append((sc, s))
37	            end = REACH if n == 0 else 512
38	            def least(e, n=n, pair=pair, s=s, table=slice(end - width, end)):
39	                h, at = 2 * pair + e, s[e][:, : table.stop - table.start]
40	                nc.vector.tensor_tensor_reduce(
41	                    at, at, k.alibi[:, h, table], scale=1.0, scalar=-MASKED, op0=ALU.add, op1=ALU.min,
42	                    accum_out=low[n][:, h : h + 1],
43	                )
44	            for e in range(2):
45	                dve = lambda e=e, least=least: least(e)
46	                found.append(op(f"low{2 * pair + e}.{lo}", {"dve": (0.1 + width / 960.0, dve)}, [sc], 0.1))
47	        if len(cuts) > 1:
48	            def both(heads=heads):
49	                far = k.apart[:, heads]
50	                nc.vector.tensor_tensor(low[1][:, heads], low[1][:, heads], far, ALU.add)
51	                nc.vector.tensor_tensor(low[0][:, heads], low[0][:, heads], low[1][:, heads], ALU.min)
52	                nc.vector.tensor_tensor(bias[1][:, heads], low[0][:, heads], far, ALU.subtract)
53	            found = [op(f"both{pair}", {"dve": (0.2, both)}, found, 0.1)]
54	        for e in range(2):
55	            h, p = 2 * pair + e, Later(lambda: k.next("p", [P, NB * P], BF, 4))
56	            exps = []
57	            for n, (lo, hi) in enumerate(cuts):
58	                def act(n=n, lo=lo, hi=hi, e=e, h=h, p=p, s=tiles[n][1]):
59	                    nc.scalar.activation(p.opened()[:, lo:hi], s[e][:, : hi - lo], ACTF.Exp, bias=bias[n][:, h : h + 1], scale=-1.0)
60	                free = k.p_read[-4:-3]
61	                ready = found if len(cuts) > 1 else [found[e]]
62	                exps.append(op(f"exp{h}.{lo}", {"act": (act_us(hi - lo), act)}, [*ready, *free], 0.2, closes=[(tiles[n][0], f"s{e}")]))
63	            k.last_exp = exps[-1]
64	            t = Later(lambda: k.acc("t", (P, NB, P), BF, name="turned"))
65	            def turn_p(p=p, t=t):
66	                return turn(nc, [(t.opened()[:, b, :], p[:, block(b)]) for b in range(j + 1)], k.ident)
67	            a = op(f"turn{h}", {"pe": (mm_us(P, j + 1), turn_p)}, exps, 0.2, opens="t")
68	            k.p_read.append(a)
69	            pt = Later(lambda: k.next("pt", [P, NB, P], BF, 4))
70	            out = lambda engine, pt=pt, t=t: copy(nc, engine, pt.open()[:, : j + 1, :], t[:, : j + 1, :])
71	            ways = {
72	                "dve": (0.08 + dve_us(keys, 2), lambda out=out: out(DVE)), "act": (act_us(keys), lambda out=out: out(ACT)),
73	            }
74	            b = op(f"turned{h}", ways, [a, *k.pt_read[-4:-3]], 0.1, closes=[a])
75	            def weigh(h=h, pt=pt):
76	                small.opened()
77	                return chain(nc, weighted()[:, h, :], [(pt[:, n, :], k.v[:, n, h, :]) for n in range(j + 1)])
78	            opens = None if first else "pv"
79	            us, values = mm_us(DH + 1, j + 1), [k.v_done[n] for n in range(j + 1)]
80	            c = op(f"pv{h}", {"pe": (us, weigh)}, [b, *values, first], 0.0, opens=opens)
81	            first = first or c
82	            k.pt_read.append(c)
83	            pv_done.append(c)
84	    mix = k.next("mix", [P, HC, DH], BF, 2)
85	    def divide():
~~~

The layout diff gives t one bank, and the attention lines show that turn{h} claims it and turned{h} closes it. The grep pointed to lib/concourse/tile_rust.pyi lines 111 to 174. What does tile with offset promise when a newer tile takes the bytes of one that is still to be read?

~~~text
$ cat -n lib/concourse/tile_rust.pyi | sed -n '100,178p'
(library or docs, not printed)
~~~

The claim on t is the candidate, and its failure could be a bad read or a stop in Tile over tile slots. Which lines of docs speak of release, reuse of a slot by a newer tile, or a read of an older tile?

~~~text
$ grep -rnE '(releas|reus|stale|older tile|same (bytes|offset|slot)|slot).*(tile|tensor|read|deadlock)' docs
(library or docs, not printed)
~~~

docs/trainium-docs/programming-models/02-tile.md line 48 speaks of waits between tiles placed by offset on shared bytes. For a turned copy emitted after the next turn on t, does that page tell a bad read from a cycle of waits?

~~~text
$ cat -n docs/trainium-docs/programming-models/02-tile.md | sed -n '46,62p'
(library or docs, not printed)
~~~

For tiles placed by offset, docs/trainium-docs/programming-models/02-tile.md line 48 holds back a tile's first write until every tile that was written before it on those bytes has been used for the last time, so dropping the t claim might only delay work. Lines 46 to 62 of that page name no failure kind for that turned copy. A read emitted before its writer is another case. Does exp without its wait on both fail as a read of unwritten bias?

In src/falcon/attention.py line 61 exp waits for found, which is the op both from line 53 when there are two cuts. The planner picks the engine with the earliest start and, among its ops within 0.02 of that start, goes by prio and then seq, and that wait alone puts exp behind the writes of low and bias in the emitted order. With a wait for the scores, exp for j of 4 and more likely precedes both, whose two cuts of low must first run on DVE. Its bias operand for the far cut is then likely read before any write, and the simulator should stop on uninitialized bytes of bias.

~~~diff
--- a/src/falcon/attention.py
+++ b/src/falcon/attention.py
@@ -58,7 +58,7 @@
                 def act(n=n, lo=lo, hi=hi, e=e, h=h, p=p, s=tiles[n][1]):
                     nc.scalar.activation(p.opened()[:, lo:hi], s[e][:, : hi - lo], ACTF.Exp, bias=bias[n][:, h : h + 1], scale=-1.0)
                 free = k.p_read[-4:-3]
-                ready = found if len(cuts) > 1 else [found[e]]
+                ready = [tiles[n][0]] if len(cuts) > 1 else [found[e]]
                 exps.append(op(f"exp{h}.{lo}", {"act": (act_us(hi - lo), act)}, [*ready, *free], 0.2, closes=[(tiles[n][0], f"s{e}")]))
             k.last_exp = exps[-1]
             t = Later(lambda: k.acc("t", (P, NB, P), BF, name="turned"))
~~~

Bad read: the simulator likely stops in an exp activation of att4 that reads low0 or bias before both has written it, reported as uninitialized or as potentially conflicting with another tensor's bytes.

~~~text
tile_stack_falcon_hunyuan_whisper.py: 52 modules, 3599 lines
E   concourse.bass_interp.WorkerFailure: Worker process crashed during simulation: 1 (exit code 1), 2 (exit code 1), 3 (exit code 1), 4 (exit code 1), 5 (exit code 1), 6 (exit code 1), 7 (exit code 1), 8 (exit code 1)
E   Worker 1 raised RuntimeError: Attempt to read data for sbuf tensor bias_80_184 (id: 85) accessed memory that's uninitialized [len(self.mem_ids) = 589]
E   caused by RuntimeError: in instruction I-1947: OpDebugInfo(OpDebugInfoData { op_name: None, tensorizer_id: None, filename: Some("tile_stack_falcon_hunyuan_whisper.py"), lineno: Some(2055), bass_funcname: Some("falcon_attention__plan_attention.<locals>.act"), kernel_name: Some("test_tile_stack_falcon_hunyuan_whisper:timed_kernel/att4"), 
E   (The other workers' errors are in this exception's `raised`, and on stderr.)
1 failed
~~~

## Why

In src/falcon/attention.py, with two cuts, each exp depends on the op both of its pair, which writes the far cut's bias tile after the pair's low ops. The changed kernel passed with that dependency. With the scores op in its place, worker 1 stopped in the act function of att4 on uninitialized bytes of bias_80_184, which bears out this one dependency. The runs do not isolate the slot waits on p and pt, the claim on t beside warm_v, the ln2 tiles that may use bank 5, or d0 and d1 on banks 2 and 3.

In these runs the kernel held where exp depended, directly or through other ops, on the ops that compute its shift, and failed where, with two cuts, a dependency on the scores took the place of that one.

Read before the verdict: src/common/layout.py:1-70, src/common/arena.py:1-80, src/common/planner.py:1-80, src/falcon/ln1.py:48-125, src/common/planner.py:80-140, src/falcon/ln1.py:1-58, src/falcon/plan.py:12-75, src/falcon/oproj.py:28-105, src/hunyuan/ahead.py:66-145.
